# Will this change to a Trainium2 kernel pass its check?

The kernel runs 3 model parts in a row (switch, bloom560, glmedge) on the 8 cores of one Trainium2 chip. It is written with Tile and Bass and kept as a source tree under src/, which a build step joins into one file. The check builds it, runs it in the instruction-level simulator with the race detector on, and compares the outputs with a reference. The source before the change passes.

## The change

~~~diff
--- a/src/bloom560/load.py
+++ b/src/bloom560/load.py
@@ -1,5 +1,3 @@
-from src.common import columns
-from src.common.kernel import src
 def load_qkv(k, zeros):
     st, a, ins = k.stream, k.a, k.ins
     k.pool.wait(k.nc.sync, zeros)
@@ -8,16 +6,6 @@
         st.load(a.wraw2, a.wraw2[:, i, :, :], w[0:768, :].rearrange("(p k) c -> p k c", p=128))
         st.load(a.wext2, a.wext2[0:42, i, :, :], w[768:1020, :].rearrange("(p k) c -> p k c", p=42))
         st.load(a.wext2, a.wext2[42:43, i, 0:4, :], w[1020:1024, :].rearrange("(p k) c -> p k c", p=1))
-    for ext, name in ((a.gx2, "bloom560_g_a"), (a.bx2, "bloom560_b_a")):
-        columns.direct(k, ext, name, 6, first=768, rows=42)
-        st.load(ext, ext[42:43, 0:4], ins[name][1020:1024].rearrange("(p k) -> p k", p=1))
-def load_vectors(k):
-    st, a, ins = k.stream, k.a, k.ins
-    for tile, name in ((a.ga2, "bloom560_g_a"), (a.ba2, "bloom560_b_a")):
-        columns.direct(k, tile, name, 6)
-    for tile, name in ((a.gm2, "bloom560_g_m"), (a.bm2, "bloom560_b_m")):
-        columns.direct(k, tile, name, 8)
-    st.load(a.slope2, a.slope2[:], src(ins["bloom560_slope"], 0, (0, 128), (1, 2)))
 def load_out_projection(k, halves):
     w = k.ins["bloom560_w_o"][:, :].rearrange("(k p) c -> p k c", p=128)
     for h in halves:
--- a/src/bloom560/outproj.py
+++ b/src/bloom560/outproj.py
@@ -1,5 +1,6 @@
 from src.bloom560.config import EPS, KT
 from src.common.arena import BF
+from src.common.columns import eight
 from src.common.kernel import ACTF, ALU
 from src.common.warm import warm
 HALVES = ((0, 512), (512, 1024))
@@ -43,7 +44,7 @@
             last = nc.tensor.transpose(zt[:, i, :], a.z3[:, t::KT], a.ident[:])
         pe.wait(eng, pe(last))
         for i, t in enumerate(tiles):
-            out, g, b = a.h3t[:, t, :], a.gm2f[:, t : t + 1], a.bm2f[:, t : t + 1]
+            out, g, b = a.h3t[:, t, :], eight(a, "bloom560_g_m", t), eight(a, "bloom560_b_m", t)
             if eng is s:
                 ready[t] = act, act(s.activation(out, zt[:, i, :], ACTF.Identity, bias=b, scale=g))
             else:
--- a/src/bloom560/plan.py
+++ b/src/bloom560/plan.py
@@ -17,8 +17,7 @@
     **stack(A0 + 38_944, ("y1b", [1024], BF), ("brow2", [2, 1024], BF), end=A0 + 45_088),
     **stack(
         A0 + 47_136,
-        ("slope2", [2], BF), ("ga2", [6], BF), ("ba2", [6], BF), ("gx2", [6], BF), ("bx2", [6], BF), ("ga2f", [6], F32), ("gx2f", [6], F32),
-        ("gm2", [8], BF), ("bm2", [8], BF), ("gm2f", [8], F32), ("bm2f", [8], F32), ("negm2", [16], F32), ("rec2", [8], F32), ("bias2", [4], F32), ("st2", [4, 6], F32), ("mv2", [2], F32), ("shift2", [1], F32), end=A0 + 48_160,
+        ("colv", [64], F32), ("ba2", [6], BF), ("bx2", [6], BF), ("negm2", [16], F32), ("rec2", [8], F32), ("bias2", [4], F32), ("st2", [4, 6], F32), ("mv2", [2], F32), ("shift2", [1], F32), end=A0 + 48_160,
     ),
 }
 
--- a/src/bloom560/prepare.py
+++ b/src/bloom560/prepare.py
@@ -4,8 +4,7 @@
 from src.common.kernel import ACTF, ALU
 def zero(k):
     a, g = k.a, k.nc.gpsimd
-    for tile in (a.gx2, a.bx2):
-        g.memset(tile[:], 0.0)
+    g.memset(a.six[:, 1024:], 0.0)
     return k.pool(g.memset(a.wext2[:, :, 4:6, :], 0.0))
 def pad(k):
     a, v = k.a, k.nc.vector
@@ -17,28 +16,23 @@
     a, g, v, s, pool, dve, act = k.a, k.nc.gpsimd, k.nc.vector, k.nc.scalar, k.pool, k.dve, k.act
     ints = a.alibi2[:, 1, :].bitcast(a.counti.dtype)
     pool.wait(v, pool(g.iota(ints, pattern=[[1, 1024]], base=-896, channel_multiplier=-1)))
-    dve.wait(v, dve(v.tensor_scalar_mul(a.alibi2[:, 0, :], ints, a.slope2[:, 0:1])))
+    dve.wait(v, dve(v.tensor_scalar_mul(a.alibi2[:, 0, :], ints, columns.slope(a, 0))))
     yield
-    scaled = dve(v.tensor_scalar_mul(a.alibi2[:, 1, :], ints, a.slope2[:, 1:2]))
+    scaled = dve(v.tensor_scalar_mul(a.alibi2[:, 1, :], ints, columns.slope(a, 1)))
     yield
     dve.wait(g, scaled)
     for h in range(2):
         out = a.alibi2[:, h, :]
         last = g.affine_select(out=out, in_=out, pattern=[[-1, 1024]], compare_op=ALU.is_ge, fill=-BIG, base=896, channel_multiplier=1)
     pool(last)
-    for f, b in ((a.ga2f, a.ga2), (a.gx2f, a.gx2), (a.gm2f, a.gm2)):
-        v.tensor_copy(f[:], b[:])
-    cast = dve(v.tensor_copy(a.bm2f[:], a.bm2[:]))
-    dve.wait(s, cast)
-    dve.wait(v, cast)
     scaled = None
     for t in range(KIN + 1):
         if scaled is not None:
             act.wait(v, scaled)
             out = a.wqkv2[0:43, t - 1, :, :]
-            dve(v.scalar_tensor_tensor(out, a.wext2[0:43, :, t - 1, :], a.gx2f[0:43, t - 1 : t], out, op0=ALU.mult, op1=ALU.add))
+            dve(v.scalar_tensor_tensor(out, a.wext2[0:43, :, t - 1, :], columns.ext(a, "bloom560_g_a", t - 1), out, op0=ALU.mult, op1=ALU.add))
         if t < KIN:
-            scaled = act(s.activation(a.wqkv2[:, t, :, :], a.wraw2[:, :, t, :], ACTF.Copy, scale=a.ga2f[:, t : t + 1]))
+            scaled = act(s.activation(a.wqkv2[:, t, :, :], a.wraw2[:, :, t, :], ACTF.Copy, scale=columns.six(a, "bloom560_g_a", t)))
         yield
 def biases(k):
     nc, a, v, pe, dve = k.nc, k.a, k.nc.vector, k.pe, k.dve
--- a/src/bloom560/sections.py
+++ b/src/bloom560/sections.py
@@ -42,10 +42,9 @@
     with section(
         k, "bloom_mlp",
         pe="ps zeros ones brow2 ident y0b got2 wo2 z3 h3t hid2 y1b " + " ".join(f"wd2_{i}" for i in range(8)),
-        act="ps zeros mv2 shift2 z3 h3t gm2f bm2f hid2 cols r3 gate3",
-        dve="g3 g3f w3u",
+        act="ps zeros mv2 shift2 z3 h3t hid2 cols r3 gate3",
+        dve="w3u colv",
     ):
-        gain = glm_load.load_gain(k)
         touch(k, pe="wo2 wu2_0 wu2_3 wu2_6 wu2_2 wu2_7 wd2_0 wd2_1", act="hid2", dve="z3 h3t")
         rest(k, "mix2")
         late = load.load_down(k, range(5, 8))
@@ -53,7 +52,7 @@
         warm(k, 2, 4)
         ticks = outproj.project(k)
         k.pe.wait(nc.sync, ticks[-1])
-        loaded = glm_load.load_gate_up(k) | {"g": gain}
+        loaded = glm_load.load_gate_up(k)
         ready = outproj.norm(k, ticks)
         glm_front.own_rows(k)
         finished(k, k.dve, "own3")
@@ -66,11 +65,11 @@
         fold.multiply("gate")
         finished(k, k.act, "w3g")
         fold.multiply("up")
-        finished(k, k.act, "g3f", "w3u")
+        finished(k, k.act, "w3u")
         fold.add("gate", range(8))
         done = mlp.down(k, gelu, late)
         warm(k, 3, 10)
         glm_front.scale(k, glm_front.round_rows(k, done, lambda: fold.add("up", range(4))))
-        finished(k, k.dve, *"ps st2 mv2 shift2 z3 h3t gm2f bm2f junk3 r3 strip3 w3g z4".split())
+        finished(k, k.dve, *"ps st2 mv2 shift2 z3 h3t junk3 r3 strip3 w3g z4".split())
         fold.add("up", range(4, 8))
 
--- a/src/common/columns.py
+++ b/src/common/columns.py
@@ -1,15 +1,53 @@
 from src.common.arena import BF
+SIXES, EIGHTS = ("bloom560_g_a", "bloom560_b_a", "switch_g_m"), ("bloom560_g_m", "bloom560_b_m", "glmedge_g_m", "glmedge_g_m")
+EXT, EIGHT, SLOPE = 18, 30, 62
 QUADS, ROWS = "bloom560_b_up", ("bloom560_b_q", "bloom560_b_k", "bloom560_b_v")
 AT = {QUADS: 0} | {name: 32 + i for i, name in enumerate(ROWS)}
 NT = 32 + len(ROWS)
-def direct(k, tile, name, n, first=0, rows=128):
-    vec = k.ins[name][:]
-    return k.stream.load(tile, tile[0:rows, 0:n], vec[first : first + rows * n].rearrange("(p c) -> p c", c=n))
-def load_turned(k):
-    a, st, ins = k.a, k.stream, k.ins
+def load_gain(k):
+    return k.stream.load(k.a.garow, k.a.garow[0:1, :], k.ins["switch_g_a"][:].unsqueeze(0))
+def turn_gain(k, out):
+    for i in range(6):
+        last = k.nc.tensor.matmul(out[:, i : i + 1], k.a.garow[0:1, i::6], k.a.ident[0:1, 0:1], start=True, stop=True)
+    return k.pe(last)
+def load_rows(k):
+    a, st, ins, got = k.a, k.stream, k.ins, []
+    for i, name in enumerate(SIXES):
+        vec = ins[name][:]
+        got.append(st.load(a.six, a.six[i : i + 1, 0 : vec.shape[0]], vec.unsqueeze(0)))
+    for i, name in enumerate(EIGHTS[:2]):
+        got.append(st.load(a.eight, a.eight[i : i + 1, :], ins[name][:].unsqueeze(0)))
+    got.append(st.load(a.eight, a.eight[2:4, :], ins["glmedge_g_m"][:].rearrange("(h f) -> h f", h=2)))
+    got.append(st.load(a.sloperow, a.sloperow[0:1, :], ins["bloom560_slope"][:].unsqueeze(0)))
     for i, name in enumerate(ROWS):
         st.load(a.vrows, a.vrows[i : i + 1, :], ins[name][:].unsqueeze(0))
     st.load(a.vquads, a.vquads[0:8, :], ins[QUADS][:].rearrange("(c f) -> c f", c=8))
+    return got
+def columns(k, out):
+    a, nc, v, ident = k.a, k.nc, k.nc.vector, k.a.ident
+    put = lambda at, rows, x, m=128: nc.tensor.matmul(out[0:m, at : at + rows], x, ident[0:rows, 0:rows], start=True, stop=True)
+    for i in range(6):
+        put(3 * i, 3, a.six[0:3, i:768:6])
+        put(EXT + 2 * i, 2, a.six[0:2, 768 + i : 768 + i + 6 * 42 + 1 : 6], 43)
+    for i in range(8):
+        put(EIGHT + 4 * i, 4, a.eight[0:4, i::8])
+    k.pe.wait(v, k.pe(nc.tensor.matmul(out[:, SLOPE : SLOPE + 2], a.ones[0:1, :], a.sloperow[0:1, :], start=True, stop=True)))
+    v.tensor_copy(a.colv[:, 0:EXT], out[:, 0:EXT])
+    v.tensor_copy(a.colv[0:43, EXT:EIGHT], out[0:43, EXT:EIGHT])
+    v.tensor_copy(a.ba2[:], out[:, 1:EXT:3])
+    v.tensor_copy(a.bx2[0:43, :], out[0:43, EXT + 1 : EIGHT : 2])
+    return k.dve(v.tensor_copy(a.colv[:, EIGHT:], out[:, EIGHT : SLOPE + 2]))
+def six(a, name, i):
+    at = 3 * i + SIXES.index(name)
+    return a.colv[:, at : at + 1]
+def ext(a, name, i):
+    at = EXT + 2 * i + SIXES.index(name)
+    return a.colv[0:43, at : at + 1]
+def eight(a, name, i, half=0):
+    at = EIGHT + 4 * i + EIGHTS.index(name) + half
+    return a.colv[:, at : at + 1]
+def slope(a, head):
+    return a.colv[:, SLOPE + head : SLOPE + head + 1]
 def turn(k, out):
     a, t, n, out = k.a, k.nc.tensor, len(ROWS), out.bitcast(BF)
     for i in range(4):
--- a/src/common/constants.py
+++ b/src/common/constants.py
@@ -1,12 +1,11 @@
-import concourse.bass as bass
-from src.common.arena import BF, C0, F32, stack
+from src.common.arena import BF, C0, F32, I32, stack
 from src.common.columns import NT
 from src.common.kernel import ALU
 PLAN = stack(
     C0,
     ("vrows", [128], BF), ("vquads", [512], BF),
     ("cols", [NT], F32),
-    ("ga1", [6], BF), ("gm1", [6], BF), ("ga1f", [6], F32), ("gm1f", [6], F32),
+    ("ga1f", [6], F32), ("index", [1], I32), ("sloperow", [2], BF),
     ("ident", [128], BF),
     ("flip", [128], BF),
     ("below", [128], BF),
@@ -14,22 +13,28 @@
     ("ones", [128], BF),
     ("zeros", [512], BF),
     ("same16", [16], BF),
-    ("side", [4], F32),
-    ("sides", [2], F32),
+    ("side", [2], F32),
 )
-ALL = "side ident flip below blocks ones zeros count pos16 counti"
+ALL = "side ident flip below blocks ones zeros count pos16 counti row16 same16 owner"
 def ramp(k, tile, fill, compare, pattern, base=0, step=1):
     return k.nc.gpsimd.affine_select(out=tile, in_=tile, pattern=pattern, compare_op=compare, fill=fill, base=base, channel_multiplier=step)
 def begin(k):
     a, g, pool = k.a, k.nc.gpsimd, k.pool
+    numbers(k, pool(g.iota(a.counti[:, 252:253], pattern=[[0, 1]], base=0, channel_multiplier=1)))
     g.memset(a.zeros[:], 0.0)
     g.memset(a.side[:], 1.0)
     pool.wait(g, pool(g.memset(a.ident[:], 0.0)))
     ramp(k, a.ident[:], 1.0, ALU.not_equal, [[-1, 128]])
-    for i in range(3):
-        base, step = (-64, 1) if i == 1 else (63, -1)
+    for i in range(2):
+        base, step = (-64, 1) if i else (63, -1)
         last = ramp(k, a.side[:, i : i + 1], 0.0, ALU.is_ge, [[0, 1]], base=base, step=step)
     return pool(last)
+def numbers(k, counted):
+    a, v, dve = k.a, k.nc.vector, k.dve
+    k.pool.wait(v, counted)
+    v.tensor_scalar(a.counti[:, 253:254], a.counti[:, 252:253], 15, None, op0=ALU.bitwise_and)
+    dve.wait(v, dve(v.tensor_scalar(a.counti[:, 254:255], a.counti[:, 252:253], 2, 7, op0=ALU.logical_shift_right, op1=ALU.bitwise_and)))
+    dve(v.tensor_copy(a.row16[:, 0:2], a.counti[:, 253:255]))
 def build(k):
     a, g, pool = k.a, k.nc.gpsimd, k.pool
     for tile in (a.flip, a.below, a.blocks):
@@ -44,14 +49,7 @@
     pool.wait(g, pool(g.tensor_copy(a.count[:], a.counti[:])))
     pool.wait(g, pool(g.iota(a.counti[:, 0:32], pattern=[[16, 2], [1, 16]], base=0, channel_multiplier=0)))
     pool.wait(g, pool(g.tensor_copy(a.pos16[:].rearrange("p a j -> p (a j)"), a.counti[:, 0:32])))
-    return pool(g.iota(a.counti[:, 0:1], pattern=[[0, 1]], base=0, channel_multiplier=1))
-def sides(k, early):
-    k.pool.wait(k.nc.vector, early)
-    return k.dve(k.nc.vector.tensor_copy(k.a.sides[:], k.a.side[:, bass.ds(k.half, 2)]))
-def build_rows(k):
-    a, v, dve = k.a, k.nc.vector, k.dve
-    dve.wait(v, dve(v.tensor_scalar(a.counti[:, 0:1], a.counti[:, 0:1], 15, None, op0=ALU.bitwise_and)))
-    dve.wait(v, dve(v.tensor_copy(a.row16[:, 0:1], a.counti[:, 0:1])))
-    v.tensor_scalar(a.same16[:], a.count[:, 0:16], a.row16[:, 0:1], None, op0=ALU.is_equal)
-    return dve(v.tensor_scalar(a.row16[:, 1:2], a.row16[:, 0:1], 16.0, None, op0=ALU.add))
+    g.tensor_scalar(a.same16[:], a.count[:, 0:16], a.row16[:, 0:1], None, op0=ALU.is_equal)
+    pool.wait(g, pool(g.tensor_scalar(a.owner[:], a.count[:, 0:8].unsqueeze(2).broadcast_to([128, 8, 16]), a.row16[:, 1:2], None, op0=ALU.is_equal)))
+    return pool(g.tensor_scalar(a.row16[:, 1:2], a.row16[:, 0:1], 16.0, None, op0=ALU.add))
 
--- a/src/common/kernel.py
+++ b/src/common/kernel.py
@@ -1,5 +1,6 @@
 import concourse.bass as bass
 from concourse import mybir
+from src.common.arena import I32
 from src.common.order import Counter
 from src.common.stream import Stream
 ALU, ACTF, AX = mybir.AluOpType, mybir.ActivationFunctionType, mybir.AxisListType
@@ -11,14 +12,11 @@
         self.stream = Stream(tc)
         self.pool, self.pe = Counter(tc, "pool", nc.gpsimd), Counter(tc, "pe", nc.tensor)
         self.act, self.dve = Counter(tc, "act", nc.scalar), Counter(tc, "dve", nc.vector)
-        self.pid = nc.vector.partition_id()
-        self.half = self.pid % 2
-        self.half_t = nc.tensor.partition_id() % 2
-    def find_half(self):
-        self.half_s = self.nc.scalar.partition_id() % 2
-    def find_index(self):
-        self.pid_sp = self.nc.sync.partition_id()
-        self.half_sp = self.pid_sp % 2
+    def load_index(self):
+        return self.stream.load(self.a.index, self.a.index[0:1, 0:1], self.nc.partition_id_tensor[0:1, 0:1].bitcast(I32))
+    def find(self, engine, ticket):
+        engine.wait_ge(*ticket)
+        return engine.value_load(self.a.index[0:1, 0:1], min_val=0, max_val=7)
 def src(ap, offset, *dims):
     return bass.AP(ap, offset, [list(d) for d in dims])
 def chain(nc, out, pairs):
--- a/src/glmedge/load.py
+++ b/src/glmedge/load.py
@@ -1,6 +1,3 @@
-def load_gain(k):
-    st, a, g = k.stream, k.a, k.ins["glmedge_g_m"]
-    return [st.load(a.g3, a.g3[:, h, :], g[1024 * h : 1024 * h + 1024].rearrange("(p k) -> p k", p=128)) for h in range(2)]
 def load_gate_up(k):
     st, a, got = k.stream, k.a, {}
     for name, tile in (("gate", a.w3g), ("up", a.w3u)):
--- a/src/glmedge/mlp.py
+++ b/src/glmedge/mlp.py
@@ -1,4 +1,5 @@
 from src.common.arena import BF
+from src.common.columns import eight
 from src.common.kernel import ACTF, ALU
 from src.common.order import finished
 from src.common.stream import landed
@@ -7,14 +8,11 @@
 class Fold:
     def __init__(self, k, loaded):
         self.k, self.loaded, self.ticks = k, loaded, {}
-        landed(k.nc.vector, *loaded["g"])
-        self.gain = k.dve(k.nc.vector.tensor_copy(k.a.g3f[:], k.a.g3[:]))
     def multiply(self, name):
         k, s = self.k, self.k.nc.scalar
-        k.dve.wait(s, self.gain)
         landed(s, self.loaded[name][0])
         w = k.a.w3g if name == "gate" else k.a.w3u
-        self.ticks[name] = [k.act(s.activation(w[:, 0, t, :], w[:, 0, t, :], ACTF.Copy, scale=k.a.g3f[:, 0, t : t + 1])) for t in range(KT)]
+        self.ticks[name] = [k.act(s.activation(w[:, 0, t, :], w[:, 0, t, :], ACTF.Copy, scale=eight(k.a, "glmedge_g_m", t))) for t in range(KT)]
     def add(self, name, tiles):
         k, v = self.k, self.k.nc.vector
         if 0 in tiles:
@@ -22,7 +20,7 @@
         w = k.a.w3g if name == "gate" else k.a.w3u
         for t in tiles:
             k.act.wait(v, self.ticks[name][t])
-            last = v.scalar_tensor_tensor(w[:, 0, t, :], w[:, 1, t, :], k.a.g3f[:, 1, t : t + 1], w[:, 0, t, :], op0=ALU.mult, op1=ALU.add)
+            last = v.scalar_tensor_tensor(w[:, 0, t, :], w[:, 1, t, :], eight(k.a, "glmedge_g_m", t, 1), w[:, 0, t, :], op0=ALU.mult, op1=ALU.add)
         k.dve(last)
 def turn(k):
     nc, a, act = k.nc, k.a, k.act
--- a/src/glmedge/plan.py
+++ b/src/glmedge/plan.py
@@ -9,7 +9,7 @@
     **stack(A0 + 45_088, ("x4n", [1024], BF)),
     **stack(
         A0 + 38_400,
-        ("own3", [128], BF), ("r3", [2], F32), ("g3", [2, 8], BF), ("g3f", [2, 8], F32),
+        ("own3", [128], BF), ("r3", [2], F32),
         end=A0 + 38_944,
     ),
     **stack(A0 + 48_160, ("strip3", [240], BF)),
--- a/src/schedule.py
+++ b/src/schedule.py
@@ -13,8 +13,8 @@
         exchange(k, [(a.got1[:], a.mix1[:])], rearrange=HEADS)
         switch.dispatch(k)
         exchange(k, [(a.sent_in[:], a.sent[:])], rearrange=ROWS, sizes=dict(j=16))
+        switch.expert(k)
         flag = read_flag(k)
-        switch.expert(k)
         exchange(k, [(a.back_in[:], a.back[:])], rearrange=ROWS, sizes=dict(j=16))
         fallback(k, flag)
         bloom.begin(k)
--- a/src/switch/experts.py
+++ b/src/switch/experts.py
@@ -1,3 +1,4 @@
+from src.common.columns import six
 from src.common.kernel import ACTF, ALU, chain
 from src.switch.config import FT, KT, SLOTS
 from src.switch.outproj import WIDE
@@ -12,7 +13,7 @@
         eng, c = (nc.scalar, k.act) if on_act else (nc.vector, k.dve)
         pe.wait(eng, pe(last))
         for t in tiles:
-            scale = a.gm1f[:, t : t + 1]
+            scale = six(a, "switch_g_m", t)
             ins = nc.scalar.activation(a.hc[:, t, :], outs[t], ACTF.Copy, scale=scale) if on_act else nc.vector.tensor_scalar_mul(a.hc[:, t, :], outs[t], scale)
             ticks.append((c, c(ins)))
     return ticks
--- a/src/switch/fallback.py
+++ b/src/switch/fallback.py
@@ -1,5 +1,6 @@
 import concourse.bass as bass
 from src.common.arena import BF
+from src.common.columns import six
 from src.common.kernel import ACTF, ALU, chain
 from src.switch.config import E, FT, KT
 from src.switch.outproj import WIDE
@@ -9,7 +10,7 @@
     for t in range(KT):
         nc.tensor.transpose(turned[:, 128 * t : 128 * t + 128], a.h1[:, t::KT], a.ident[:])
     for t in range(KT):
-        nc.vector.tensor_scalar_mul(a.ft[:, t, :], turned[:, 128 * t : 128 * t + 128], a.gm1f[:, t : t + 1])
+        nc.vector.tensor_scalar_mul(a.ft[:, t, :], turned[:, 128 * t : 128 * t + 128], six(a, "switch_g_m", t))
     nc.vector.memset(a.facc[:], 0.0)
 def part(k, e, m):
     nc, a, ins, out = k.nc, k.a, k.ins, k.a.bank(3)
@@ -21,7 +22,7 @@
         chain(nc, out[:, 128 * i : 128 * i + 128], ((a.fw[:, i, t, :], a.ft[:, t, :]) for t in range(KT)))
     nc.scalar.activation(a.frelu[:], out[:, 0:128], ACTF.Relu)
     nc.vector.tensor_tensor(a.fhid[:], a.frelu[:], out[:, 128:256], op=ALU.mult)
-    nc.vector.tensor_copy(a.fgate[:], a.gownf[:, bass.ds(e, 1)])
+    nc.vector.tensor_copy(a.fgate[:], a.gown[:, bass.ds(e, 1)])
     for lo, hi in WIDE:
         y = a.ps[:, 2048 + lo : 2048 + hi]
         nc.tensor.matmul(y, a.fhid[:], a.fd[:, lo:hi], start=True, stop=True)
--- a/src/switch/front.py
+++ b/src/switch/front.py
@@ -3,11 +3,9 @@
 from src.common.norm import mean_square
 from src.switch.config import D, EPS, KT
 TURNED = (0, 4, 5)
-def load_x(k, j):
-    half, i = j // 2, 2 * (j % 2)
-    x = k.ins["switch_x"][512 * half : 512 * half + 512, :].rearrange("(p i) f -> p i f", i=4)
-    ticket = k.stream.load(k.a.x1all, k.a.x1all[:, 2 * j : 2 * j + 2, :], x[:, i : i + 2, :])
-    return {2 * j: ticket, 2 * j + 1: ticket}
+def load_x(k, n):
+    x = k.ins["switch_x"][512 * n : 512 * n + 512, :].rearrange("(p i) f -> p i f", i=4)
+    return dict.fromkeys(range(4 * n, 4 * n + 4), k.stream.load(k.a.x1all, k.a.x1all[:, 4 * n : 4 * n + 4, :], x))
 class Tokens:
     def __init__(self, k, got):
         self.k, self.got, self.ticks = k, got, {}
--- a/src/switch/plan.py
+++ b/src/switch/plan.py
@@ -4,7 +4,7 @@
 N0 = WU2 + 37_376
 PLAN = {
     **stack(E0, ("w_e_gate", [6, 1536], BF), ("w_e_up", [6, 1536], BF), ("w_e_down", [12, 768], BF), end=WU2),
-    **stack(N0, ("w_raw", [3, 6, 192], BF)),
+    **stack(N0, ("w_raw", [3, 6, 192], BF), ("six", [1032], BF), ("eight", [1024], BF), end=N0 + 11_520),
     **stack(N0 + 11_520, ("wo1", [8, 768], BF), end=WU2 + 65_536),
     **stack(WU2 + 28_672, ("xo", [768], BF)),
     **stack(WU2 + 30_720, ("bias_a", [1920], BF), ("bias_b", [1408], BF), end=N0),
@@ -19,6 +19,7 @@
         ("sent_in", [2, 768], BF), ("back_in", [2, 768], BF),
     ),
     **stack(WU2 + 21_504, ("junk_v", [768], BF), ("junk_s", [768], BF)),
+    **stack(WU2 + 16_384, ("garow", [768], BF)),
     **stack(
         A0,
         ("h1", [768], BF), ("sent", [2, 768], BF), ("hc", [6, SLOTS], BF), ("hid1", [12, 192], BF), ("eo", [2, 768], BF),
@@ -40,7 +41,7 @@
     ("pos16", [2, 16], F32),
     ("row16", [2], F32),
     ("counti", [256], I32),
-    ("gown", [8], BF), ("gownf", [8], F32), ("gall", [8, 8], BF), ("mown", [8], BF), ("mall", [8, 8], BF), ("sums", [8], F32), ("mine", [8], BF), ("core", [1], F32), ("owner", [8, 16], BF), ("split", [8, 8], BF),
+    ("gown", [8], BF), ("gall", [8, 8], BF), ("mown", [8], BF), ("mall", [8, 8], BF), ("sums", [8], F32), ("mine", [8], BF), ("owner", [8, 16], BF), ("split", [8, 8], BF),
     ("rank", [8], F32), ("val", [2, 2], F32), ("nrow", [2], F32), ("nrowb", [2], BF), ("cnt", [64], F32), ("selg", [2, 128], BF), ("ncmax", [12], F32), ("flag", [2], I32), end=WU2 + 65_536,
 )
 
--- a/src/switch/qkv.py
+++ b/src/switch/qkv.py
@@ -7,11 +7,17 @@
 def tiles(half, back=False):
     x = half.rearrange("p (t u) -> p t u", t=4)
     return (x[:, :, ::-1] if back else x).rearrange("p t (q i) -> p t q i", i=4)
-def load_w(k, names):
+def load_w(k):
     a, ins = k.a, k.ins
-    return {m: k.stream.load(a.w_raw, a.w_raw[:, m, :, :], ins[f"switch_w_{'qkv'[m]}"][:, :].rearrange("(p k) c -> p k c", p=128)) for m in names}
+    return {m: k.stream.load(a.w_raw, a.w_raw[:, m, :, :], ins[f"switch_w_{'qkv'[m]}"][:, :].rearrange("(p k) c -> p k c", p=128)) for m in (K, Q, V)}
+def own_first(k, got, half):
+    g, w, ticks = k.nc.gpsimd, k.a.w_raw, {}
+    for m in (K, Q, V):
+        g.wait_ge(*got[m])
+        ticks[m] = k.pool(g.tensor_copy(w[:, m, :, 0:64], w[:, m, :, bass.ds(half * 128, 64)]))
+    return ticks
 def heads(k, m, t):
-    return k.a.w_raw[:, m, t, bass.ds(k.half_t * 64, 128)]
+    return k.a.w_raw[:, m, t, 0:128]
 def project(k, m, n, tokens):
     nc, a = k.nc, k.a
     for t in range(KT):
@@ -31,9 +37,9 @@
 def own(k, n, ready):
     cols = slice(512 * n, 512 * n + 512)
     ready[0].wait(k.nc.vector, ready[1])
-    return k.dve(k.nc.vector.tensor_scalar_mul(k.a.qa1[:, cols], k.a.qf1[:, cols], k.a.sides[:, 0:1]))
+    return k.dve(k.nc.vector.tensor_scalar_mul(k.a.qa1[:, cols], k.a.qf1[:, cols], k.a.side[:, 0:1]))
 def shared(k):
-    return k.dve(k.nc.vector.tensor_scalar_mul(k.a.qb1[:], k.a.qf1[:, bass.ds(k.half * 512, 512)], k.a.sides[:, 1:2]))
+    return k.dve(k.nc.vector.tensor_scalar_mul(k.a.qb1[:], k.a.qf1[:, bass.ds(k.half * 512, 512)], k.a.side[:, 1:2]))
 VALUES = (2, 5)
 def project_v(k, n, tokens, parts):
     nc, a = k.nc, k.a
@@ -47,8 +53,5 @@
     a, s = k.a, k.nc.scalar
     k.pe.wait(s, projected)
     k.pool.wait(s, ones)
-    v = a.bank(VALUES[n]).rearrange("p (i c) -> p i c", i=4)
-    for head, at in ((0, k.half_s * 64), (1, 64 - k.half_s * 64)):
-        last = s.copy(a.v1[:, 4 * n : 4 * n + 4, head, 0:64], v[:, :, bass.ds(at, 64)])
-    return k.act(last)
+    return k.act(s.copy(a.v1[:, 4 * n : 4 * n + 4, :, 0:64], a.bank(VALUES[n]).rearrange("p (i h c) -> p i h c", i=4, h=2)))
 
--- a/src/switch/route.py
+++ b/src/switch/route.py
@@ -10,14 +10,10 @@
 def masks(k):
     nc, a, v, dve, ps = k.nc, k.a, k.nc.vector, k.dve, k.a.bank(7)
     warm(k, 6, 1)
-    v.tensor_copy(a.gownf[:], a.gown[:])
-    v.tensor_scalar(a.mall[:], a.gall[:], 0.0, None, op0=ALU.not_equal)
-    dve.wait(v, dve(v.tensor_scalar(a.counti[:, 1:2], a.counti[:, 0:1], 2, 7, op0=ALU.logical_shift_right, op1=ALU.bitwise_and)))
-    v.tensor_copy(a.core[:], a.counti[:, 1:2])
     v.tensor_scalar(a.mown[:], a.gown[:], 0.0, None, op0=ALU.not_equal)
+    dve.wait(v, dve(v.tensor_scalar(a.mall[:], a.gall[:], 0.0, None, op0=ALU.not_equal)))
     dve.wait(v, dve(v.tensor_reduce(a.sums[:], a.mall[:].rearrange("p i c -> p c i"), axis=AX.X, op=ALU.add)))
     v.tensor_copy(a.mine[:, 0:1], a.sums[:, bass.ds(k.pid, 1)])
-    dve.wait(v, dve(v.tensor_scalar(a.owner[:], a.count[:, 0:8].unsqueeze(2).broadcast_to([128, 8, 16]), a.core[:], None, op0=ALU.is_equal)))
     dve.wait(nc.tensor, dve(v.tensor_tensor(a.split[:], a.owner[:, :, 0:8], a.sums[:].unsqueeze(1).broadcast_to([128, 8, 8]), op=ALU.mult)))
     nc.tensor.matmul(ps[:, 0:8], a.below[:], a.mown[:], start=True, stop=True)
     nc.tensor.matmul(ps[:, 16:17], a.owner[:].rearrange("p d j -> p (d j)"), a.mine[:, 0:1], start=True, stop=True)
@@ -39,8 +35,7 @@
         last = v.tensor_tensor(sel, wide(a.rank[:]), pos, op=ALU.is_equal)
     dve(last)
     pe.wait(v, before)
-    v.tensor_copy(a.nrow[:, 1:2], ps[:, 17:18])
-    overflow(k)
+    dve(v.tensor_copy(a.nrow[:, 1:2], ps[:, 17:18]))
 def gated(k):
     a, v = k.a, k.nc.vector
     for h in range(2):
@@ -59,6 +54,7 @@
 def overflow(k):
     a, v, dve = k.a, k.nc.vector, k.dve
     one = lambda i: a.ncmax[0:1, i : i + 1]
+    dve.wait(v, dve.n)
     v.tensor_reduce(one(9), a.cnt[0:1, :], axis=AX.X, op=ALU.max)
     dve.wait(v, dve(v.tensor_reduce(a.ncmax[0:1, 0:8], a.cnt[0:1, :].rearrange("p (r c) -> p c r", c=8), axis=AX.X, op=ALU.add)))
     dve.wait(v, dve(v.tensor_reduce(one(8), a.ncmax[0:1, 0:8], axis=AX.X, op=ALU.max)))
@@ -66,6 +62,7 @@
     dve.wait(v, dve(v.tensor_scalar(one(9), one(9), float(WINDOW), None, op0=ALU.is_gt)))
     dve.wait(v, dve(v.tensor_tensor(one(10), one(8), one(9), op=ALU.max)))
     dve(v.tensor_copy(a.flag[0:1, 0:1], one(10)))
+    yield
 def turn(k, ready):
     nc, a, v = k.nc, k.a, k.nc.vector
     bank = a.bank(7, dtype=BF)
--- a/src/switch/sections.py
+++ b/src/switch/sections.py
@@ -1,51 +1,52 @@
+from itertools import chain
 from src.bloom560 import load as bloom_load
 from src.bloom560 import prepare
 from src.common import columns, constants
 from src.common.norm import LN_EXP
 from src.common.order import finished, section
-from src.common.stream import landed, rest, resume
+from src.common.stream import rest, resume
 from src.common.warm import touch, warm
 from src.switch import attention, experts, front, load, outproj, qkv, route
 def attend(k):
     nc, a = k.nc, k.a
     with section(
         k, "switch_attention",
-        pe="ps ident zeros x1all h1t w_raw qa1 qb1 k1 p1 pt1 v1 nat1 flip",
+        pe="ps ident zeros garow x1all h1t w_raw qa1 qb1 k1 p1 pt1 v1 nat1 flip",
         act="ps x1all junk_s r1 ga1f h1t qf1 k1 v1 s1 negm1 p1 pt1 mix1",
-        dve="ps ga1 ga1f x1all junk_v r1 h1t side sides k1 qf1 qa1 qb1 bias_a bias_b s1 negm1 pt1 rec1 nat1 mix1",
-        pool=constants.ALL + " gx2 bx2 wext2 v1 mix1",
+        dve="ps counti row16 ga1f x1all junk_v r1 h1t side k1 qf1 qa1 qb1 bias_a bias_b s1 negm1 pt1 rec1 nat1 mix1",
+        pool=constants.ALL + " w_raw six wext2 v1 mix1",
     ):
         nc.scalar.preload_act_table_set(LN_EXP)
-        k.find_half()
         first = constants.begin(k)
         k.pool.wait(nc.tensor, first)
         warm(k, 3, 10)
-        got_x = front.load_x(k, 0) | front.load_x(k, 1)
-        got_c = columns.direct(k, a.ga1, "switch_g_a", 6)
-        got_x |= front.load_x(k, 2)
-        got_w = qkv.load_w(k, (qkv.K,))
-        got_x |= front.load_x(k, 3)
-        got_w |= qkv.load_w(k, (qkv.Q, qkv.V))
+        got_i = k.load_index()
+        got_x = front.load_x(k, 0)
+        got_g = columns.load_gain(k)
+        got_x |= front.load_x(k, 1)
+        got_w = qkv.load_w(k)
+        k.pid, k.pid_sp = k.find(nc.vector, got_i), k.find(nc.sync, got_i)
+        k.half, k.half_s, k.half_sp = k.pid % 2, k.find(nc.scalar, got_i) % 2, k.pid_sp % 2
+        got_w = qkv.own_first(k, got_w, k.find(nc.gpsimd, got_i) % 2)
         x = front.Tokens(k, got_x)
-        sides = constants.sides(k, first)
         for i in range(4):
             x.square(i)
             if i % 2:
                 x.rstd(i // 2)
-        nc.vector.wait_ge(*got_c)
-        gain = k.dve(nc.vector.tensor_copy(a.ga1f[:], a.ga1[:]))
+        nc.tensor.wait_ge(*got_g)
+        k.pe.wait(nc.vector, columns.turn_gain(k, a.bank(1)))
+        gain = k.dve(nc.vector.tensor_copy(a.ga1f[:], a.bank(1)[:, 0:6]))
         k.dve.wait(nc.scalar, gain)
         for i in range(4):
             x.scale(i)
             if i % 2:
                 x.turn(i // 2)
-        k.find_index()
         got_b = load.load_bias(k)
         load.load_out_projection(k)
         load.load_own_tokens(k)
         route.load_gates(k)
-        columns.direct(k, a.gm1, "switch_g_m", 6)
         load.load_expert(k, "gate")
+        got_v = columns.load_rows(k)
         load.load_expert(k, "up")
         x.square(4)
         k.dve.wait(nc.vector, gain)
@@ -54,9 +55,9 @@
         x.rstd(2)
         x.out(0, 0)
         x.out(0, 2)
-        landed(nc.tensor, got_w[qkv.K])
+        k.pool.wait(nc.tensor, got_w[qkv.K])
         first_k = qkv.project(k, qkv.K, 0, x)
-        landed(nc.tensor, got_w[qkv.Q])
+        k.pool.wait(nc.tensor, got_w[qkv.Q])
         first_q = qkv.project(k, qkv.Q, 0, x)
         x.square(6)
         x.square(7)
@@ -70,18 +71,16 @@
         late = constants.build(k)
         zeros = k.pool(nc.gpsimd.memset(a.mix1[:], 0.0))
         bloom_load.load_qkv(k, prepare.zero(k))
-        bloom_load.load_vectors(k)
-        columns.load_turned(k)
         bloom_load.load_up(k, (0,))
         keys = [qkv.keys(k, 0, first_k, on_act=True)]
         for b in range(3):
             x.out(1, b)
-        landed(nc.tensor, got_w[qkv.V])
+        k.pool.wait(nc.tensor, got_w[qkv.V])
         keys[0][0].wait(nc.tensor, keys[0][1])
         qkv.project_v(k, 0, x, range(2))
         second_k = qkv.project(k, qkv.K, 1, x)
         queries = qkv.queries(k, 0, first_q, on_act=True)
-        k.dve.wait(nc.vector, sides)
+        k.pool.wait(nc.vector, first)
         own = qkv.own(k, 0, queries)
         first_v = qkv.project_v(k, 0, x, range(2, 4))
         keys.append(qkv.keys(k, 1, second_k, on_act=True))
@@ -98,44 +97,45 @@
         k, "switch_dispatch",
         pe="ps ident selg compact xo got1 wo1 sel h1 zeros below mown owner mine ones split blocks nrowb",
         act="ps zeros junk_s rr h1",
-        dve="ps gown gownf mown rank sel pos16 selg gall mall sums mine core owner split nrow nrowb cnt ncmax row16 same16 counti gm1 gm1f val compact count comb expand h1 rr",
+        dve="ps gown mown rank sel pos16 selg gall mall sums mine owner split nrow nrowb cnt row16 val compact count comb expand h1 rr",
     ):
         rest(k, "mix1")
         bloom_load.load_up(k, (1,))
         bloom_load.load_out_projection(k, (0,))
         route.masks(k)
         route.sender(k)
-        finished(k, k.dve, "flag")
         outproj.begin(k)
         touch(k, pe="wo1", act="sent", dve="h1", bank=6, spare=5)
         warm(k, 6, 2)
-        constants.build_rows(k)
-        route.gated(k)
-        k.dve(k.nc.vector.tensor_copy(a.gm1f[:], a.gm1[:]))
-        ready = route.receiver(k)
         outproj.select(k, outproj.project(k))
         finished(k, k.act, "sent")
         finished(k, k.dve, "sent")
         resume(k)
-        route.turn(k, ready)
-        warm(k, 6, 8)
+        warm(k, 6, 10)
+        route.gated(k)
+        route.turn(k, route.receiver(k))
 def expert(k):
     nc, a = k.nc, k.a
     with section(
         k, "switch_experts",
-        pe="ps sent_in compact hc w_e_gate w_e_up hid1 w_e_down expand eo zeros",
-        act="ps zeros gm1f hc relu1 eo back wraw2 ga2f wqkv2",
-        dve="ps gm1f hc relu1 hid1 eo back alibi2 slope2 ga2 gx2 gm2 bm2 ga2f gx2f gm2f bm2f wqkv2 wext2",
+        pe="ps six eight sloperow ones ident sent_in compact hc w_e_gate w_e_up hid1 w_e_down expand eo zeros",
+        act="ps zeros colv hc relu1 eo back wraw2 wqkv2",
+        dve="ps colv ba2 bx2 cnt ncmax flag hc relu1 hid1 eo back alibi2 wqkv2 wext2",
         pool="hid1 alibi2",
     ):
         touch(k, pe="compact", act="hc relu1", dve="hid1", spare=5)
-        warm(k, 6, 5)
+        columned = columns.columns(k, a.bank(7))
+        warm(k, 6, 2)
+        for engine in (nc.scalar, nc.vector, nc.tensor):
+            k.dve.wait(engine, columned)
         tail = k.pool(nc.gpsimd.memset(a.hid1[:, :, experts.SLOTS :], 0.0))
         got_down = load.load_expert(k, "down")
         bloom_load.load_out_projection(k, (1,))
-        bloom_load.load_up(k, (3, 4, 5, 6))
+        bloom_load.load_up(k, (3, 4))
+        k.pe.wait(nc.sync, k.pe.n)
+        bloom_load.load_up(k, (5, 6))
         ready = experts.compaction(k)
-        aside = prepare.alongside(k)
+        aside = chain(prepare.alongside(k), route.overflow(k))
         hid = experts.gate_up(k, ready, aside)
         for _ in aside:
             pass
~~~

## Review

The diff makes expert(k) in src/switch/sections.py build colv, ba2 and bx2 in bank 7 through columns.columns, then run compaction and gate_up. In the hunk of src/switch/experts.py the scale now comes from six. Which banks do compaction and gate_up write, which engine reads each one, and where is aside advanced?

~~~text
$ cat -n src/switch/experts.py | sed -n '1,70p'
1	from src.common.kernel import ACTF, ALU, chain
2	from src.switch.config import FT, KT, SLOTS
3	from src.switch.outproj import WIDE
4	def compaction(k):
5	    nc, a, pe = k.nc, k.a, k.pe
6	    ticks = []
7	    for bank, tiles in ((2, (0, 1)), (3, (2, 3)), (4, (4,)), (7, (5,))):
8	        outs = {t: a.bank(bank)[:, 256 * (t % 2) : 256 * (t % 2) + SLOTS] for t in tiles}
9	        for t in tiles:
10	            last = chain(nc, outs[t], ((a.sent_in[:, h, t::KT], a.compact[:, h, 0:SLOTS]) for h in range(2)))
11	        on_act = bank in (2, 4)
12	        eng, c = (nc.scalar, k.act) if on_act else (nc.vector, k.dve)
13	        pe.wait(eng, pe(last))
14	        for t in tiles:
15	            scale = a.gm1f[:, t : t + 1]
16	            ins = nc.scalar.activation(a.hc[:, t, :], outs[t], ACTF.Copy, scale=scale) if on_act else nc.vector.tensor_scalar_mul(a.hc[:, t, :], outs[t], scale)
17	            ticks.append((c, c(ins)))
18	    return ticks
19	def gate_up(k, ready, aside):
20	    nc, a, pe, dve, v, s = k.nc, k.a, k.pe, k.dve, k.nc.vector, k.nc.scalar
21	    ticks = []
22	    def arriving():
23	        for t, (c, tick) in enumerate(ready):
24	            c.wait(nc.tensor, tick)
25	            yield a.w_e_gate[:, t, 0::FT], a.hc[:, t, :]
26	    for m in range(FT):
27	        out, cols = a.bank((6, 5, 4, 7)[m % 4]), slice(m, None, FT)
28	        if m >= 4:
29	            dve.wait(nc.tensor, ticks[m - 4])
30	        if m:
31	            chain(nc, out[:, 0:SLOTS], ((a.w_e_gate[:, t, cols], a.hc[:, t, :]) for t in range(KT)))
32	        else:
33	            for t, (w, x) in enumerate(arriving()):
34	                nc.tensor.matmul(out[:, 0:SLOTS], w, x, start=t == 0, stop=t == KT - 1)
35	        tick = pe(chain(nc, out[:, 256 : 256 + SLOTS], ((a.w_e_up[:, t, cols], a.hc[:, t, :]) for t in range(KT))))
36	        pe.wait(s, tick)
37	        if m >= 2:
38	            dve.wait(s, ticks[m - 2])
39	        k.act.wait(v, k.act(s.activation(a.relu1[:, m % 2, :], out[:, 0:SLOTS], ACTF.Relu)))
40	        ticks.append(dve(v.tensor_tensor(a.hid1[:, m, 0:SLOTS], a.relu1[:, m % 2, :], out[:, 256 : 256 + SLOTS], op=ALU.mult)))
41	        next(aside, None)
42	    return ticks
43	def down(k, hid, zeros, got):
44	    nc, a, pe = k.nc, k.a, k.pe
45	    k.pool.wait(nc.tensor, zeros)
46	    done = []
47	    for (lo, hi), low, high in zip(WIDE, (2, 3), (4, 7)):
48	        first, second = a.bank(low)[:, 0 : hi - lo], a.bank(high)[:, 0 : hi - lo]
49	        for m in range(FT):
50	            k.dve.wait(nc.tensor, hid[m])
51	            if lo == 0 and m % 4 == 0:
52	                nc.tensor.wait_ge(*got[m // 4])
53	            last = nc.tensor.matmul(first, a.hid1[:, m, 0:128], a.w_e_down[:, m, lo:hi], start=m == 0, stop=m == FT - 1)
54	        pe.wait(nc.scalar, pe(last))
55	        done.append((k.act, k.act(nc.scalar.copy(a.eo[:, 0, lo:hi], first))))
56	        for m in range(FT):
57	            part = second[64 * (m % 2) : 64 * (m % 2) + 64, :]
58	            last = nc.tensor.matmul(part, a.hid1[:, m, 128:192], a.w_e_down[:, m, lo:hi], start=m < 2, stop=m >= FT - 2)
59	        pe.wait(nc.vector, pe(last))
60	        done.append((k.dve, k.dve(nc.vector.tensor_copy(a.eo[:, 1, lo:hi], second))))
61	    return done
62	def expand(k, hid, done):
63	    nc, a, pe, dve = k.nc, k.a, k.pe, k.dve
64	    dve.wait(nc.tensor, hid[FT - 1])
65	    for (lo, hi), ready, banks in zip(WIDE, (done[:2], done[2:]), ((5, 6), (3, 3))):
66	        for c, tick in ready:
67	            c.wait(nc.tensor, tick)
68	        for h in range(2):
69	            out = a.bank(banks[h])[:, (hi - lo) * h * (lo > 0) : (hi - lo) * (h * (lo > 0) + 1)]
70	            last = chain(nc, out, ((a.expand[:, s, h, :], a.eo[:, s, lo:hi]) for s in range(2)))
~~~

Compaction writes banks 2, 3, 4 and 7, lines 7 to 16; Act reads banks 2 and 4, vector the others; gate_up advances aside at line 41 after each m. Open hazards: row16 and counti between pool and vector, six and eight placement and overwrite, index waits, the bank 7 reuse, late flag. What orders pool after vector in src/common/constants.py, begin and build?

~~~text
$ cat -n src/common/constants.py | sed -n '1,60p'
1	import concourse.bass as bass
2	from src.common.arena import BF, C0, F32, stack
3	from src.common.columns import NT
4	from src.common.kernel import ALU
5	PLAN = stack(
6	    C0,
7	    ("vrows", [128], BF), ("vquads", [512], BF),
8	    ("cols", [NT], F32),
9	    ("ga1", [6], BF), ("gm1", [6], BF), ("ga1f", [6], F32), ("gm1f", [6], F32),
10	    ("ident", [128], BF),
11	    ("flip", [128], BF),
12	    ("below", [128], BF),
13	    ("blocks", [128], BF),
14	    ("ones", [128], BF),
15	    ("zeros", [512], BF),
16	    ("same16", [16], BF),
17	    ("side", [4], F32),
18	    ("sides", [2], F32),
19	)
20	ALL = "side ident flip below blocks ones zeros count pos16 counti"
21	def ramp(k, tile, fill, compare, pattern, base=0, step=1):
22	    return k.nc.gpsimd.affine_select(out=tile, in_=tile, pattern=pattern, compare_op=compare, fill=fill, base=base, channel_multiplier=step)
23	def begin(k):
24	    a, g, pool = k.a, k.nc.gpsimd, k.pool
25	    g.memset(a.zeros[:], 0.0)
26	    g.memset(a.side[:], 1.0)
27	    pool.wait(g, pool(g.memset(a.ident[:], 0.0)))
28	    ramp(k, a.ident[:], 1.0, ALU.not_equal, [[-1, 128]])
29	    for i in range(3):
30	        base, step = (-64, 1) if i == 1 else (63, -1)
31	        last = ramp(k, a.side[:, i : i + 1], 0.0, ALU.is_ge, [[0, 1]], base=base, step=step)
32	    return pool(last)
33	def build(k):
34	    a, g, pool = k.a, k.nc.gpsimd, k.pool
35	    for tile in (a.flip, a.below, a.blocks):
36	        g.memset(tile[:], 0.0)
37	    early = pool(g.memset(a.ones[:], 1.0))
38	    pool.wait(g, early)
39	    ramp(k, a.flip[:], 1.0, ALU.not_equal, [[1, 128]], base=-127)
40	    ramp(k, a.below[:], 1.0, ALU.is_ge, [[-1, 128]])
41	    ramp(k, a.blocks[:], 0.0625, ALU.is_ge, [[-16, 8], [0, 16]])
42	    g.iota(a.counti[:, 0:192], pattern=[[1, 192]], base=0, channel_multiplier=0)
43	    pool.wait(g, pool(g.iota(a.counti[:, 192:256], pattern=[[1, 64]], base=128, channel_multiplier=0)))
44	    pool.wait(g, pool(g.tensor_copy(a.count[:], a.counti[:])))
45	    pool.wait(g, pool(g.iota(a.counti[:, 0:32], pattern=[[16, 2], [1, 16]], base=0, channel_multiplier=0)))
46	    pool.wait(g, pool(g.tensor_copy(a.pos16[:].rearrange("p a j -> p (a j)"), a.counti[:, 0:32])))
47	    return pool(g.iota(a.counti[:, 0:1], pattern=[[0, 1]], base=0, channel_multiplier=1))
48	def sides(k, early):
49	    k.pool.wait(k.nc.vector, early)
50	    return k.dve(k.nc.vector.tensor_copy(k.a.sides[:], k.a.side[:, bass.ds(k.half, 2)]))
51	def build_rows(k):
52	    a, v, dve = k.a, k.nc.vector, k.dve
53	    dve.wait(v, dve(v.tensor_scalar(a.counti[:, 0:1], a.counti[:, 0:1], 15, None, op0=ALU.bitwise_and)))
54	    dve.wait(v, dve(v.tensor_copy(a.row16[:, 0:1], a.counti[:, 0:1])))
55	    v.tensor_scalar(a.same16[:], a.count[:, 0:16], a.row16[:, 0:1], None, op0=ALU.is_equal)
56	    return dve(v.tensor_scalar(a.row16[:, 1:2], a.row16[:, 0:1], 16.0, None, op0=ALU.add))
~~~

The diff's load_rows, load_index and own_first depend on tickets of k.stream, and sections.py uses rest, resume and finished. How does src/common/stream.py give semaphores and counts to loads, which queue issues them, and what do a ticket wait, rest and resume do about reuse?

~~~text
$ cat -n src/common/stream.py | sed -n '1,70p'
1	RING = 8
2	class Stream:
3	    def __init__(self, tc):
4	        self.queue = tc.nc.sync
5	        self.ring = [tc.alloc_semaphore(f"load{i}") for i in range(RING)]
6	        self.next, self.counts, self.done = 0, [0] * RING, {}
7	    def reset(self):
8	        self.counts, self.done = [0] * RING, {}
9	    def load(self, tensor, out, in_):
10	        i = self.next
11	        self.next = (i + 1) % RING
12	        sem = self.ring[i]
13	        if self.counts[i]:
14	            self.queue.wait_ge(sem, self.counts[i])
15	        self.queue.dma_start(out=out, in_=in_).then_inc(sem, 16)
16	        self.counts[i] += 16
17	        self.done.setdefault((sem, self.counts[i]), []).append(tensor[:])
18	        return sem, self.counts[i]
19	def landed(engine, *tickets):
20	    for sem, count in tickets:
21	        engine.wait_ge(sem, count)
22	def rest(k, name):
23	    k.stream.load(getattr(k.a, name), k.a.first_column(name)[0:1, :], k.ins["bloom560_b_o"][0:1].unsqueeze(0))
24	def resume(k):
25	    k.act.wait(k.stream.queue, k.act.n)
26	    k.dve.wait(k.stream.queue, k.dve.n)
~~~

The hunk of src/switch/sections.py changes the tile names per engine in section and drops the finished call for flag; order.py is imported there. What do section, finished and Counter in src/common/order.py do with these names?

~~~text
$ cat -n src/common/order.py | sed -n '1,80p'
1	from contextlib import contextmanager
2	class Counter:
3	    def __init__(self, tc, name, engine):
4	        self.sem, self.engine, self.n = tc.alloc_semaphore(name), engine, 0
5	        self.seen = {}
6	    def __call__(self, ins, by=1):
7	        ins.then_inc(self.sem, by)
8	        self.n += by
9	        return self.n
10	    def wait(self, engine, tick):
11	        if tick > self.seen.get(engine, 0):
12	            engine.wait_ge(self.sem, tick)
13	            self.seen[engine] = tick
14	    def reset(self):
15	        self.n, self.seen = 0, {}
16	def finished(k, counter, *names):
17	    k.early.setdefault((counter.sem, counter.n), []).extend(getattr(k.a, x)[:] for x in names)
18	@contextmanager
19	def section(k, name, **uses):
20	    counters = dict(pe=k.pe, act=k.act, dve=k.dve, pool=k.pool)
21	    for c in counters.values():
22	        c.reset()
23	    k.stream.reset()
24	    k.early, done = {}, {}
25	    with k.tc.tile_critical(name=name, done=done):
26	        yield
27	        for which, names in uses.items():
28	            c = counters[which]
29	            assert c.n, (name, which)
30	            done.setdefault((c.sem, c.n), []).extend(getattr(k.a, x)[:] for x in names.split())
31	        for key, tensors in (*k.early.items(), *k.stream.done.items()):
32	            done.setdefault(key, []).extend(tensors)
~~~

No pool instruction in begin or build waits for vector: build lines 42 to 47 rewrite counti, and after the diff build also reads row16 written by vector in numbers. Section lists name the tiles released at the last tick of an engine. Does a vector wait on gpsimd stand ahead of build in attend, and how does dispatch continue?

~~~text
$ cat -n src/switch/sections.py | sed -n '44,123p'
44	        load.load_out_projection(k)
45	        load.load_own_tokens(k)
46	        route.load_gates(k)
47	        columns.direct(k, a.gm1, "switch_g_m", 6)
48	        load.load_expert(k, "gate")
49	        load.load_expert(k, "up")
50	        x.square(4)
51	        k.dve.wait(nc.vector, gain)
52	        x.out(0, 1)
53	        x.square(5)
54	        x.rstd(2)
55	        x.out(0, 0)
56	        x.out(0, 2)
57	        landed(nc.tensor, got_w[qkv.K])
58	        first_k = qkv.project(k, qkv.K, 0, x)
59	        landed(nc.tensor, got_w[qkv.Q])
60	        first_q = qkv.project(k, qkv.Q, 0, x)
61	        x.square(6)
62	        x.square(7)
63	        x.rstd(3)
64	        for i in range(4, 8):
65	            x.scale(i)
66	            if i % 2:
67	                x.turn(i // 2)
68	        k.dve.wait(nc.gpsimd, k.dve.n)
69	        ones = k.pool(nc.gpsimd.memset(a.v1[:, :, :, 64:65], 1.0))
70	        late = constants.build(k)
71	        zeros = k.pool(nc.gpsimd.memset(a.mix1[:], 0.0))
72	        bloom_load.load_qkv(k, prepare.zero(k))
73	        bloom_load.load_vectors(k)
74	        columns.load_turned(k)
75	        bloom_load.load_up(k, (0,))
76	        keys = [qkv.keys(k, 0, first_k, on_act=True)]
77	        for b in range(3):
78	            x.out(1, b)
79	        landed(nc.tensor, got_w[qkv.V])
80	        keys[0][0].wait(nc.tensor, keys[0][1])
81	        qkv.project_v(k, 0, x, range(2))
82	        second_k = qkv.project(k, qkv.K, 1, x)
83	        queries = qkv.queries(k, 0, first_q, on_act=True)
84	        k.dve.wait(nc.vector, sides)
85	        own = qkv.own(k, 0, queries)
86	        first_v = qkv.project_v(k, 0, x, range(2, 4))
87	        keys.append(qkv.keys(k, 1, second_k, on_act=True))
88	        first_v = qkv.values(k, 0, first_v, ones)
89	        for ticket in got_b:
90	            nc.vector.wait_ge(*ticket)
91	        k.pool.wait(nc.vector, zeros)
92	        k.pool.wait(nc.scalar, zeros)
93	        k.pool.wait(nc.tensor, late)
94	        attention.Attention(k, x, ones, {0: [*keys, (k.dve, own)], 1: [(k.act, first_v)]}).run()
95	def dispatch(k):
96	    a = k.a
97	    with section(
98	        k, "switch_dispatch",
99	        pe="ps ident selg compact xo got1 wo1 sel h1 zeros below mown owner mine ones split blocks nrowb",
100	        act="ps zeros junk_s rr h1",
101	        dve="ps gown gownf mown rank sel pos16 selg gall mall sums mine core owner split nrow nrowb cnt ncmax row16 same16 counti gm1 gm1f val compact count comb expand h1 rr",
102	    ):
103	        rest(k, "mix1")
104	        bloom_load.load_up(k, (1,))
105	        bloom_load.load_out_projection(k, (0,))
106	        route.masks(k)
107	        route.sender(k)
108	        finished(k, k.dve, "flag")
109	        outproj.begin(k)
110	        touch(k, pe="wo1", act="sent", dve="h1", bank=6, spare=5)
111	        warm(k, 6, 2)
112	        constants.build_rows(k)
113	        route.gated(k)
114	        k.dve(k.nc.vector.tensor_copy(a.gm1f[:], a.gm1[:]))
115	        ready = route.receiver(k)
116	        outproj.select(k, outproj.project(k))
117	        finished(k, k.act, "sent")
118	        finished(k, k.dve, "sent")
119	        resume(k)
120	        route.turn(k, ready)
121	        warm(k, 6, 8)
122	def expert(k):
123	    nc, a = k.nc, k.a
~~~

Line 68 of sections.py makes gpsimd wait for the vector count before build at line 70, so the row16 and counti hazard closes. Still open are placements: garow at WU2+16384, six and eight from N0+6912, colv at A0+47136. Which switch tiles share those bytes in src/switch/plan.py, and which must be shown to start after the last read?

~~~text
$ cat -n src/switch/plan.py | sed -n '1,60p'
1	from src.common.arena import A0, BF, F32, I32, WD2, WU2, stack
2	from src.switch.config import SLOTS
3	E0 = WD2
4	N0 = WU2 + 37_376
5	PLAN = {
6	    **stack(E0, ("w_e_gate", [6, 1536], BF), ("w_e_up", [6, 1536], BF), ("w_e_down", [12, 768], BF), end=WU2),
7	    **stack(N0, ("w_raw", [3, 6, 192], BF)),
8	    **stack(N0 + 11_520, ("wo1", [8, 768], BF), end=WU2 + 65_536),
9	    **stack(WU2 + 28_672, ("xo", [768], BF)),
10	    **stack(WU2 + 30_720, ("bias_a", [1920], BF), ("bias_b", [1408], BF), end=N0),
11	    **stack(A0, ("x1all", [8, 768], BF), ("h1t", [6, 1024], BF)),
12	    **stack(A0, ("s1", [2, 1024], F32), ("p1", [2, 1024], BF), ("nat1", [4, 64], BF)),
13	    **stack(WU2 + 24_576, ("pt1", [2, 1024], BF)),
14	    **stack(A0 + 45_088, ("qf1", [1024], BF), end=A0 + 48_160),
15	    **stack(A0 + 24_576, ("qa1", [1024], BF), ("k1", [1024], BF), ("v1", [8, 2, 65], BF), ("qb1", [512], BF), ("mix1", [8, 128], BF), ("got1", [8, 128], BF)),
16	    **stack(
17	        A0 + 35_872,
18	        ("sel", [2, 128], BF), ("comb", [2, 128], BF), ("compact", [2, 256], BF), ("expand", [2, 2, 128], BF),
19	        ("sent_in", [2, 768], BF), ("back_in", [2, 768], BF),
20	    ),
21	    **stack(WU2 + 21_504, ("junk_v", [768], BF), ("junk_s", [768], BF)),
22	    **stack(
23	        A0,
24	        ("h1", [768], BF), ("sent", [2, 768], BF), ("hc", [6, SLOTS], BF), ("hid1", [12, 192], BF), ("eo", [2, 768], BF),
25	        ("back", [2, 768], BF), ("relu1", [2, SLOTS], F32), end=A0 + 22_016,
26	    ),
27	    **stack(
28	        A0 + 48_160,
29	        ("r1", [8], F32), ("negm1", [12], F32), ("rec1", [4], F32), ("rr", [2], F32), end=A0 + 48_640,
30	    ),
31	}
32	FALLBACK = stack(
33	    A0 + 18_912,
34	    ("ft", [6, 128], BF), ("facc", [768], F32), ("fw", [2, 6, 128], BF), ("fd", [768], BF), ("frelu", [128], F32),
35	    ("fhid", [128], BF), ("fgate", [1], F32), ("fterm", [2, 768], BF), end=A0 + 35_872,
36	)
37	ROUTE = stack(
38	    WU2 + 61_184,
39	    ("count", [256], F32),
40	    ("pos16", [2, 16], F32),
41	    ("row16", [2], F32),
42	    ("counti", [256], I32),
43	    ("gown", [8], BF), ("gownf", [8], F32), ("gall", [8, 8], BF), ("mown", [8], BF), ("mall", [8, 8], BF), ("sums", [8], F32), ("mine", [8], BF), ("core", [1], F32), ("owner", [8, 16], BF), ("split", [8, 8], BF),
44	    ("rank", [8], F32), ("val", [2, 2], F32), ("nrow", [2], F32), ("nrowb", [2], BF), ("cnt", [64], F32), ("selg", [2, 128], BF), ("ncmax", [12], F32), ("flag", [2], I32), end=WU2 + 65_536,
45	)
~~~

The same tiles may also collide with tiles of the later stages or with the common region. Which plan lines of src place stacks at WU2, N0, A0 and E0, and where do they define the wu2 chunks?

~~~text
$ grep -rnE 'stack\(|WU2|N0 |A0 =|C0 =|wext2|wraw2|wqkv2.*\[|half_t|half_s\b|find_half|find_index|pid' src
src/bloom560/sections.py:25:        pe="ps ident vrows vquads wraw2 ba2 wext2 bx2 wqkv2 zall2_0 zall2_1 vt2 qa2 qb2 k2 p2 pt2 v2 nat2 zeros",
src/bloom560/plan.py:1:from src.common.arena import A0, BF, F32, W0, WD2, WO2, WQ2, WU2, stack
src/bloom560/plan.py:4:    **{f"wu2_{c}": (WU2 + 8192 * c, [4096], BF) for c in range(8)},
src/bloom560/plan.py:5:    **stack(WO2, ("wo2", [8, 1024], BF)),
src/bloom560/plan.py:6:    **stack(WQ2, ("wraw2", [3, 6, 128], BF), ("wqkv2", [6, 3, 128], BF), end=A0),
src/bloom560/plan.py:7:    **stack(WU2 + 16_384, ("wext2", [3, 6, 128], BF), end=WU2 + 21_504),
src/bloom560/plan.py:8:    **stack(W0 + 40_960, ("s2", [2, 1024], F32), ("p2", [2, 1024], BF), ("pt2", [2, 1024], BF), end=W0 + 57_344),
src/bloom560/plan.py:9:    **stack(W0 + 57_344, ("alibi2", [2, 1024], F32), end=WU2),
src/bloom560/plan.py:10:    **stack(
src/bloom560/plan.py:15:    **stack(A0 + 22_016, ("zall2_0", [8, 6, 64], BF), ("zall2_1", [8, 6, 64], BF), ("mix2", [8, 128], BF), ("got2", [8, 128], BF)),
src/bloom560/plan.py:16:    **stack(A0 + 22_016, ("hid2", [32, 128], BF), ("h3t", [8, 128], BF), ("z3", [1024], BF)),
src/bloom560/plan.py:17:    **stack(A0 + 38_944, ("y1b", [1024], BF), ("brow2", [2, 1024], BF), end=A0 + 45_088),
src/bloom560/plan.py:18:    **stack(
src/bloom560/prepare.py:9:    return k.pool(g.memset(a.wext2[:, :, 4:6, :], 0.0))
src/bloom560/prepare.py:38:            out = a.wqkv2[0:43, t - 1, :, :]
src/bloom560/prepare.py:39:            dve(v.scalar_tensor_tensor(out, a.wext2[0:43, :, t - 1, :], a.gx2f[0:43, t - 1 : t], out, op0=ALU.mult, op1=ALU.add))
src/bloom560/prepare.py:41:            scaled = act(s.activation(a.wqkv2[:, t, :, :], a.wraw2[:, :, t, :], ACTF.Copy, scale=a.ga2f[:, t : t + 1]))
src/bloom560/prepare.py:52:            nc.tensor.matmul(out, a.wraw2[:, m, t, :], a.ba2[:, t : t + 1], start=t == 0, stop=False)
src/bloom560/prepare.py:54:            last = nc.tensor.matmul(out, a.wext2[0:43, m, t, :], a.bx2[0:43, t : t + 1], start=False, stop=t == KIN - 1)
src/bloom560/load.py:8:        st.load(a.wraw2, a.wraw2[:, i, :, :], w[0:768, :].rearrange("(p k) c -> p k c", p=128))
src/bloom560/load.py:9:        st.load(a.wext2, a.wext2[0:42, i, :, :], w[768:1020, :].rearrange("(p k) c -> p k c", p=42))
src/bloom560/load.py:10:        st.load(a.wext2, a.wext2[42:43, i, 0:4, :], w[1020:1024, :].rearrange("(p k) c -> p k c", p=1))
src/bloom560/qkv.py:15:            last = nc.tensor.matmul(bank.rearrange("p (b r j) -> p b r j", b=2, r=8), a.wqkv2[:, t, m, :], z[:, t, :, :, :], start=t == 0, stop=t == KIN - 1)
src/switch/sections.py:16:        pool=constants.ALL + " gx2 bx2 wext2 v1 mix1",
src/switch/sections.py:19:        k.find_half()
src/switch/sections.py:42:        k.find_index()
src/switch/sections.py:127:        act="ps zeros gm1f hc relu1 eo back wraw2 ga2f wqkv2",
src/switch/sections.py:128:        dve="ps gm1f hc relu1 hid1 eo back alibi2 slope2 ga2 gx2 gm2 bm2 ga2f gx2f gm2f bm2f wqkv2 wext2",
src/switch/route.py:9:    st.load(a.gown, a.gown[:], src(g, k.pid_sp * 256, (2048, 4), (8, 32), (1, 8)))
src/switch/route.py:19:    v.tensor_copy(a.mine[:, 0:1], a.sums[:, bass.ds(k.pid, 1)])
src/switch/plan.py:1:from src.common.arena import A0, BF, F32, I32, WD2, WU2, stack
src/switch/plan.py:4:N0 = WU2 + 37_376
src/switch/plan.py:6:    **stack(E0, ("w_e_gate", [6, 1536], BF), ("w_e_up", [6, 1536], BF), ("w_e_down", [12, 768], BF), end=WU2),
src/switch/plan.py:7:    **stack(N0, ("w_raw", [3, 6, 192], BF)),
src/switch/plan.py:8:    **stack(N0 + 11_520, ("wo1", [8, 768], BF), end=WU2 + 65_536),
src/switch/plan.py:9:    **stack(WU2 + 28_672, ("xo", [768], BF)),
src/switch/plan.py:10:    **stack(WU2 + 30_720, ("bias_a", [1920], BF), ("bias_b", [1408], BF), end=N0),
src/switch/plan.py:11:    **stack(A0, ("x1all", [8, 768], BF), ("h1t", [6, 1024], BF)),
src/switch/plan.py:12:    **stack(A0, ("s1", [2, 1024], F32), ("p1", [2, 1024], BF), ("nat1", [4, 64], BF)),
src/switch/plan.py:13:    **stack(WU2 + 24_576, ("pt1", [2, 1024], BF)),
(80 lines in all)
~~~

garow (1536 bytes at WU2+16384) shares bytes with wext2, but gpsimd waits at line 68 after the gain copy; six and eight (from WU2+44288, at most to their stack's end at N0+11520) lie in wu2_5, now loaded after the PE count. The dispatch order is open: which banks, tiles and waits do masks, sender, gated, receiver, overflow and turn use in src/switch/route.py?

~~~text
$ cat -n src/switch/route.py | sed -n '7,86p'
7	    g, st, a = k.ins["switch_gates"], k.stream, k.a
8	    st.load(a.gall, a.gall[:], g[:, :].rearrange("(p i) c -> p i c", i=8))
9	    st.load(a.gown, a.gown[:], src(g, k.pid_sp * 256, (2048, 4), (8, 32), (1, 8)))
10	def masks(k):
11	    nc, a, v, dve, ps = k.nc, k.a, k.nc.vector, k.dve, k.a.bank(7)
12	    warm(k, 6, 1)
13	    v.tensor_copy(a.gownf[:], a.gown[:])
14	    v.tensor_scalar(a.mall[:], a.gall[:], 0.0, None, op0=ALU.not_equal)
15	    dve.wait(v, dve(v.tensor_scalar(a.counti[:, 1:2], a.counti[:, 0:1], 2, 7, op0=ALU.logical_shift_right, op1=ALU.bitwise_and)))
16	    v.tensor_copy(a.core[:], a.counti[:, 1:2])
17	    v.tensor_scalar(a.mown[:], a.gown[:], 0.0, None, op0=ALU.not_equal)
18	    dve.wait(v, dve(v.tensor_reduce(a.sums[:], a.mall[:].rearrange("p i c -> p c i"), axis=AX.X, op=ALU.add)))
19	    v.tensor_copy(a.mine[:, 0:1], a.sums[:, bass.ds(k.pid, 1)])
20	    dve.wait(v, dve(v.tensor_scalar(a.owner[:], a.count[:, 0:8].unsqueeze(2).broadcast_to([128, 8, 16]), a.core[:], None, op0=ALU.is_equal)))
21	    dve.wait(nc.tensor, dve(v.tensor_tensor(a.split[:], a.owner[:, :, 0:8], a.sums[:].unsqueeze(1).broadcast_to([128, 8, 8]), op=ALU.mult)))
22	    nc.tensor.matmul(ps[:, 0:8], a.below[:], a.mown[:], start=True, stop=True)
23	    nc.tensor.matmul(ps[:, 16:17], a.owner[:].rearrange("p d j -> p (d j)"), a.mine[:, 0:1], start=True, stop=True)
24	    k.pe.wait(v, k.pe(nc.tensor.matmul(ps[0:1, 64:128], a.ones[:, 0:1], a.split[:].rearrange("p r c -> p (r c)"), start=True, stop=True)))
25	def sender(k):
26	    nc, a, v, dve, pe, ps = k.nc, k.a, k.nc.vector, k.dve, k.pe, k.a.bank(7)
27	    warm(k, 6, 3)
28	    dve(v.tensor_copy(a.nrowb[:, 0:1], ps[:, 16:17]))
29	    v.tensor_copy(a.nrow[:, 0:1], ps[:, 16:17])
30	    v.tensor_copy(a.cnt[0:1, :], ps[0:1, 64:128])
31	    ranks = dve(v.scalar_tensor_tensor(a.rank[:], ps[:, 0:8], 1.0, a.mown[:], op0=ALU.add, op1=ALU.mult))
32	    dve.wait(nc.tensor, ranks)
33	    before = pe(nc.tensor.matmul(ps[:, 17:18], a.blocks[:], a.nrowb[:, 0:1], start=True, stop=True))
34	    dve.wait(v, ranks)
35	    dve.wait(v, dve(v.tensor_scalar(a.rank[:], a.rank[:], -1.0, None, op0=ALU.add)))
36	    wide = lambda x: x.unsqueeze(2).broadcast_to([128, 8, 16])
37	    for h in range(2):
38	        sel, pos = a.sel[:, h, :].rearrange("p (c j) -> p c j", c=8), a.pos16[:, h, :].unsqueeze(1).broadcast_to([128, 8, 16])
39	        last = v.tensor_tensor(sel, wide(a.rank[:]), pos, op=ALU.is_equal)
40	    dve(last)
41	    pe.wait(v, before)
42	    v.tensor_copy(a.nrow[:, 1:2], ps[:, 17:18])
43	    overflow(k)
44	def gated(k):
45	    a, v = k.a, k.nc.vector
46	    for h in range(2):
47	        sel, selg = (x[:, h, :].rearrange("p (c j) -> p c j", c=8) for x in (a.sel, a.selg))
48	        last = v.tensor_tensor(selg, sel, a.gown[:].unsqueeze(2).broadcast_to([128, 8, 16]), op=ALU.mult)
49	    return k.dve(last)
50	def receiver(k):
51	    a, v, dve = k.a, k.nc.vector, k.dve
52	    dve.wait(v, dve.n)
53	    v.tensor_scalar(a.val[:, 0, :], a.row16[:], a.nrow[:, 0:1], None, op0=ALU.is_lt)
54	    dve.wait(v, dve(v.tensor_scalar(a.val[:, 1, :], a.row16[:], a.nrow[:, 1:2], 1.0, op0=ALU.add, op1=ALU.add)))
55	    dve.wait(v, dve(v.tensor_tensor(a.val[:, 0, :], a.val[:, 0, :], a.val[:, 1, :], op=ALU.mult)))
56	    dve.wait(v, dve(v.tensor_scalar(a.val[:, 0, :], a.val[:, 0, :], -1.0, None, op0=ALU.add)))
57	    v.tensor_scalar(a.compact[:, 0, :], a.count[:], a.val[:, 0, 0:1], None, op0=ALU.is_equal)
58	    return dve(v.tensor_scalar(a.compact[:, 1, :], a.count[:], a.val[:, 0, 1:2], None, op0=ALU.is_equal))
59	def overflow(k):
60	    a, v, dve = k.a, k.nc.vector, k.dve
61	    one = lambda i: a.ncmax[0:1, i : i + 1]
62	    v.tensor_reduce(one(9), a.cnt[0:1, :], axis=AX.X, op=ALU.max)
63	    dve.wait(v, dve(v.tensor_reduce(a.ncmax[0:1, 0:8], a.cnt[0:1, :].rearrange("p (r c) -> p c r", c=8), axis=AX.X, op=ALU.add)))
64	    dve.wait(v, dve(v.tensor_reduce(one(8), a.ncmax[0:1, 0:8], axis=AX.X, op=ALU.max)))
65	    dve.wait(v, dve(v.tensor_scalar(one(8), one(8), float(SLOTS), None, op0=ALU.is_gt)))
66	    dve.wait(v, dve(v.tensor_scalar(one(9), one(9), float(WINDOW), None, op0=ALU.is_gt)))
67	    dve.wait(v, dve(v.tensor_tensor(one(10), one(8), one(9), op=ALU.max)))
68	    dve(v.tensor_copy(a.flag[0:1, 0:1], one(10)))
69	def turn(k, ready):
70	    nc, a, v = k.nc, k.a, k.nc.vector
71	    bank = a.bank(7, dtype=BF)
72	    k.dve.wait(nc.tensor, ready)
73	    for h in range(2):
74	        nc.tensor.transpose(bank[:, 128 * h : 128 * h + 128], a.selg[:, h, :], a.ident[:])
75	        for s in range(2):
76	            last = nc.tensor.transpose(bank[:, 256 + 256 * s + 128 * h : 384 + 256 * s + 128 * h], a.compact[:, h, 128 * s : 128 * s + 128], a.ident[:])
77	    k.pe.wait(v, k.pe(last))
78	    v.tensor_copy(a.comb[:].rearrange("p h t -> p (h t)"), bank[:, 0:256])
79	    k.dve(v.tensor_copy(a.expand[:].rearrange("p s h t -> p (s h t)"), bank[:, 256:768]))
~~~

The diff moves gated and receiver behind project and select and behind resume in dispatch. Which banks do project and select of src/switch/outproj.py write, which engine reads them, and do they read sel, selg, compact or comb?

~~~text
$ cat -n src/switch/outproj.py | sed -n '1,75p'
1	from src.common.arena import BF
2	from src.common.kernel import ACTF, ALU
3	from src.common.norm import mean_square
4	from src.common.warm import warm
5	from src.switch.config import D, EPS
6	WIDE = ((0, 512), (512, 768))
7	def begin(k):
8	    for lo, hi in WIDE:
9	        k.nc.tensor.matmul(k.a.ps[:, lo:hi], k.a.ident[:], k.a.xo[:, lo:hi], start=True, stop=False)
10	def project(k):
11	    nc, a = k.nc, k.a
12	    ticks = []
13	    for lo, hi in WIDE:
14	        for r in range(8):
15	            last = nc.tensor.matmul(a.ps[:, lo:hi], a.got1[:, r, :], a.wo1[:, r, lo:hi], start=False, stop=r == 7)
16	        ticks.append(k.pe(last))
17	    return ticks
18	def select(k, ticks):
19	    nc, a, pe, act, dve = k.nc, k.a, k.pe, k.act, k.dve
20	    v, s = nc.vector, nc.scalar
21	    for i, (lo, hi) in enumerate(WIDE):
22	        pe.wait(s, ticks[i])
23	        squared = act(mean_square(nc, s, a.junk_s[:, lo:hi], a.ps[:, lo:hi], D, a.rr[:, i : i + 1]))
24	        if i == 0:
25	            act.wait(v, squared)
26	            first = dve(v.tensor_scalar(a.rr[:, 0:1], a.rr[:, 0:1], EPS, None, op0=ALU.add))
27	    act.wait(s, squared)
28	    dve.wait(s, first)
29	    act.wait(s, act(s.activation(a.rr[:, 1:2], a.rr[:, 1:2], ACTF.Ln, bias=a.rr[:, 0:1])))
30	    rstd = act(s.activation(a.rr[:, 0:1], a.rr[:, 1:2], ACTF.Exp, scale=-0.5))
31	    warm(k, 6, 6)
32	    act.wait(v, rstd)
33	    act.wait(s, rstd)
34	    wide = dve(v.tensor_scalar_mul(a.h1[:, 0:512], a.ps[:, 0:512], a.rr[:, 0:1]))
35	    act.wait(nc.tensor, act(s.activation(a.h1[:, 512:D], a.ps[:, 512:D], ACTF.Copy, scale=a.rr[:, 0:1])))
36	    for lo, hi in WIDE[::-1]:
37	        if lo == 0:
38	            dve.wait(nc.tensor, wide)
39	        for h, eng, c, copy in ((1, v, dve, v.tensor_copy), (0, s, act, s.copy)):
40	            rows = a.ps[:, 1024 * (h + 1) + lo : 1024 * (h + 1) + hi]
41	            pe.wait(eng, pe(nc.tensor.matmul(rows, a.sel[:, h, :], a.h1[:, lo:hi], start=True, stop=True)))
42	            c(copy(a.sent[:, h, lo:hi], rows))
~~~

gated runs after select, whose vector wait on rstd (line 32) follows Act's wait for first (line 28), a later tick than sel; receiver waits dve.n, and nrow is now ticked. Open: names the diff removes, flag ordering, and index readers. Which lines still use half_s, gm1f, sides, gownf or the removed functions?

~~~text
$ grep -rnE 'half_t|half_s|\.half\b|k\.pid|gm1f|gownf|\.sides|a\.core|build_rows|load_turned|columns\.|import.*columns|load_vectors|load_gain|[gb]m2f|g3f|read_flag|load_up\(|load_w\(' src
src/bloom560/sections.py:36:        load.load_up(k, (2, 7))
src/bloom560/sections.py:45:        act="ps zeros mv2 shift2 z3 h3t gm2f bm2f hid2 cols r3 gate3",
src/bloom560/sections.py:46:        dve="g3 g3f w3u",
src/bloom560/sections.py:48:        gain = glm_load.load_gain(k)
src/bloom560/sections.py:69:        finished(k, k.act, "g3f", "w3u")
src/bloom560/sections.py:74:        finished(k, k.dve, *"ps st2 mv2 shift2 z3 h3t gm2f bm2f junk3 r3 strip3 w3g z4".split())
src/bloom560/plan.py:21:        ("gm2", [8], BF), ("bm2", [8], BF), ("gm2f", [8], F32), ("bm2f", [8], F32), ("negm2", [16], F32), ("rec2", [8], F32), ("bias2", [4], F32), ("st2", [4, 6], F32), ("mv2", [2], F32), ("shift2", [1], F32), end=A0 + 48_160,
src/bloom560/outproj.py:46:            out, g, b = a.h3t[:, t, :], a.gm2f[:, t : t + 1], a.bm2f[:, t : t + 1]
src/bloom560/prepare.py:2:from src.common import columns
src/bloom560/prepare.py:29:    for f, b in ((a.ga2f, a.ga2), (a.gx2f, a.gx2), (a.gm2f, a.gm2)):
src/bloom560/prepare.py:31:    cast = dve(v.tensor_copy(a.bm2f[:], a.bm2[:]))
src/bloom560/prepare.py:45:    pe.wait(v, pe(columns.turn(k, a.bank(7))))
src/bloom560/prepare.py:46:    cols = dve(v.tensor_copy(a.cols[:], a.bank(7).bitcast(BF)[:, 0 : columns.NT]))
src/bloom560/prepare.py:57:    at = columns.AT["bloom560_b_q"]
src/bloom560/load.py:1:from src.common import columns
src/bloom560/load.py:12:        columns.direct(k, ext, name, 6, first=768, rows=42)
src/bloom560/load.py:14:def load_vectors(k):
src/bloom560/load.py:17:        columns.direct(k, tile, name, 6)
src/bloom560/load.py:19:        columns.direct(k, tile, name, 8)
src/bloom560/load.py:25:def load_up(k, chunks):
src/switch/experts.py:15:            scale = a.gm1f[:, t : t + 1]
src/switch/fallback.py:12:        nc.vector.tensor_scalar_mul(a.ft[:, t, :], turned[:, 128 * t : 128 * t + 128], a.gm1f[:, t : t + 1])
src/switch/fallback.py:24:    nc.vector.tensor_copy(a.fgate[:], a.gownf[:, bass.ds(e, 1)])
src/switch/fallback.py:37:def read_flag(k):
src/switch/sections.py:3:from src.common import columns, constants
src/switch/sections.py:24:        got_c = columns.direct(k, a.ga1, "switch_g_a", 6)
src/switch/sections.py:26:        got_w = qkv.load_w(k, (qkv.K,))
src/switch/sections.py:28:        got_w |= qkv.load_w(k, (qkv.Q, qkv.V))
src/switch/sections.py:30:        sides = constants.sides(k, first)
src/switch/sections.py:47:        columns.direct(k, a.gm1, "switch_g_m", 6)
src/switch/sections.py:73:        bloom_load.load_vectors(k)
src/switch/sections.py:74:        columns.load_turned(k)
src/switch/sections.py:75:        bloom_load.load_up(k, (0,))
src/switch/sections.py:101:        dve="ps gown gownf mown rank sel pos16 selg gall mall sums mine core owner split nrow nrowb cnt ncmax row16 same16 counti gm1 gm1f val compact count comb expand h1 rr",
src/switch/sections.py:104:        bloom_load.load_up(k, (1,))
src/switch/sections.py:112:        constants.build_rows(k)
src/switch/sections.py:114:        k.dve(k.nc.vector.tensor_copy(a.gm1f[:], a.gm1[:]))
src/switch/sections.py:127:        act="ps zeros gm1f hc relu1 eo back wraw2 ga2f wqkv2",
src/switch/sections.py:128:        dve="ps gm1f hc relu1 hid1 eo back alibi2 slope2 ga2 gx2 gm2 bm2 ga2f gx2f gm2f bm2f wqkv2 wext2",
src/switch/sections.py:136:        bloom_load.load_up(k, (3, 4, 5, 6))
(73 lines in all)
~~~

The hunks make gpsimd run tensor_scalar with is_equal, value_load run on four engines, and a SBUF word hold the core number through partition_id_tensor. Where do the definitions of value_load, partition_id_tensor, partition_id and tile_critical stand in lib?

~~~text
$ grep -rnE 'def value_load|partition_id_tensor|def partition_id|def tile_critical|def wait_ge|def values_load|num_registers|def alloc_register' lib/concourse
(library or docs, not printed)
~~~

The prepare.py import of columns stands at line 2, and wu2_2 and wu2_7 load only in src/bloom560/sections.py line 36. The 73 matches were cut at 40, so half_s readers stay unseen. How do read_flag and fallback read flag, gown and the gain, and with which waits?

~~~text
$ cat -n src/switch/fallback.py | sed -n '1,70p'
1	import concourse.bass as bass
2	from src.common.arena import BF
3	from src.common.kernel import ACTF, ALU, chain
4	from src.switch.config import E, FT, KT
5	from src.switch.outproj import WIDE
6	def tokens(k):
7	    nc, a = k.nc, k.a
8	    turned = a.bank(2, dtype=BF)[:, 0:768]
9	    for t in range(KT):
10	        nc.tensor.transpose(turned[:, 128 * t : 128 * t + 128], a.h1[:, t::KT], a.ident[:])
11	    for t in range(KT):
12	        nc.vector.tensor_scalar_mul(a.ft[:, t, :], turned[:, 128 * t : 128 * t + 128], a.gm1f[:, t : t + 1])
13	    nc.vector.memset(a.facc[:], 0.0)
14	def part(k, e, m):
15	    nc, a, ins, out = k.nc, k.a, k.ins, k.a.bank(3)
16	    columns = bass.ds(m * 128, 128)
17	    for i, name in enumerate(("gate", "up")):
18	        nc.sync.dma_start(out=a.fw[:, i, :, :], in_=ins[f"switch_w_{name}"][bass.ds(e, 1), :, columns].rearrange("e (p k) f -> p (e k) f", p=128))
19	    nc.sync.dma_start(out=a.fd[:], in_=ins["switch_w_down"][bass.ds(e, 1), columns, :].rearrange("e p f -> p (e f)"))
20	    for i in range(2):
21	        chain(nc, out[:, 128 * i : 128 * i + 128], ((a.fw[:, i, t, :], a.ft[:, t, :]) for t in range(KT)))
22	    nc.scalar.activation(a.frelu[:], out[:, 0:128], ACTF.Relu)
23	    nc.vector.tensor_tensor(a.fhid[:], a.frelu[:], out[:, 128:256], op=ALU.mult)
24	    nc.vector.tensor_copy(a.fgate[:], a.gownf[:, bass.ds(e, 1)])
25	    for lo, hi in WIDE:
26	        y = a.ps[:, 2048 + lo : 2048 + hi]
27	        nc.tensor.matmul(y, a.fhid[:], a.fd[:, lo:hi], start=True, stop=True)
28	        nc.vector.scalar_tensor_tensor(a.facc[:, lo:hi], y, a.fgate[:], a.facc[:, lo:hi], op0=ALU.mult, op1=ALU.add)
29	def add(k):
30	    nc, a = k.nc, k.a
31	    nc.vector.tensor_copy(a.fterm[:, 0, :], a.facc[:])
32	    nc.vector.tensor_tensor(a.fterm[:, 1, :], a.facc[:], a.fterm[:, 0, :], op=ALU.subtract)
33	    for i in range(2):
34	        for lo, hi in WIDE:
35	            nc.tensor.matmul(a.ps[:, lo:hi], a.ident[:], a.fterm[:, i, lo:hi], start=False, stop=i == 1, skip_group_check=True)
36	    nc.vector.memset(a.comb[:], 0.0)
37	def read_flag(k):
38	    return k.nc.values_load(k.a.flag[0:1, 0:1], min_val=0, max_val=1)
39	def fallback(k, flag):
40	    with k.tc.If(flag != 0, preferred_fallthrough_block=False):
41	        tokens(k)
42	        with k.tc.For_i(0, E, 1) as e, k.tc.For_i(0, FT, 1) as m:
43	            part(k, e, m)
44	        add(k)
~~~

The last lines showed read_flag as a plain values_load of flag and fallback without tickets of its own, reading gownf (gown after the diff) and the gain on vector; its ordering likely comes from Tile. Not read: the readers of half_s, front.py, order inside lib, and gpsimd restrictions. These stay open with small weight. Does the check agree that the kernel passes?

## Verdict

1. The change loads vectors as rows, brings switch_g_a through bank 1 into ga1f and the rows of six, eight and sloperow through bank 7 into colv, ba2 and bx2, reads the core number from index, and moves owner, flag and receiver work.
2. counti and row16: numbers writes them on vector; build rewrites and reads them on gpsimd. sections.py line 68 makes gpsimd wait for the vector count before build at line 70. Closed.
3. garow shares WU2+16384 with wext2. The gain copy on vector follows the PE turn, and line 68 covers it before prepare.zero; load_qkv waits for zeros. Closed.
4. six and eight end at N0+11520 at the latest, where wo1 starts, but inside wu2_5. This weighs most: sync now waits for the PE count holding the last matmul of columns before load_up (5, 6). Closed.
5. Bank 7 and colv: Act, vector and PE wait for columned before compaction (experts.py lines 4 to 18) reads colv and rewrites bank 7. Closed.
6. Tickets: stream.py lines 13 to 16 wait before a semaphore is reused. Closed.
7. gated and receiver: select's rstd wait follows first, a vector tick later than sel; nrow has a tick and receiver waits dve.n. Closed.
8. flag: overflow runs inside expert, read_flag follows expert, wu2_7 loads in bloom560/sections.py line 36. Cross-section order by Tile and gpsimd operation support were not read; open, likely harmless.

Forecast: passes.

## The check

~~~text
tile_stack_switch_bloom560_glmedge.py: 40 modules, 1773 lines
Relative error of output 0 in the simulator: 4.139e-03
Relative error of output 1 in the simulator: 6.875e-03
Relative error of output 2 in the simulator: 7.987e-03
1 passed
~~~

## What the pass rests on

The check answered that the kernel passes, with three relative errors below 1e-2. The wait of sync for the PE count ahead of load_up (5, 6) guards six and eight. Which other waits on the sync queue exist in src that could order the load of wu2_5 after the PE reads anyway?

~~~text
$ grep -rnE 'wait\((k\.)?(nc|n|self\.k\.nc|k\.nc)?\.?sync|stream\.queue|sync\.wait|nc\.sync' src
src/bloom560/sections.py:35:        k.dve.wait(k.nc.sync, biases)
src/bloom560/sections.py:54:        k.pe.wait(nc.sync, ticks[-1])
src/bloom560/sections.py:61:        k.pe.wait(nc.sync, k.pe.n)
src/bloom560/load.py:3:    k.pool.wait(k.nc.sync, zeros)
src/switch/fallback.py:19:        nc.sync.dma_start(out=a.fw[:, i, :, :], in_=ins[f"switch_w_{name}"][bass.ds(e, 1), :, columns].rearrange("e (p k) f -> p (e k) f", p=128))
src/switch/fallback.py:20:    nc.sync.dma_start(out=a.fd[:], in_=ins["switch_w_down"][bass.ds(e, 1), columns, :].rearrange("e p f -> p (e f)"))
src/switch/sections.py:28:        k.pid, k.pid_sp = k.find(nc.vector, got_i), k.find(nc.sync, got_i)
src/switch/sections.py:135:        k.pe.wait(nc.sync, k.pe.n)
src/common/stream.py:4:        self.queue = tc.nc.sync
src/common/stream.py:25:    k.act.wait(k.stream.queue, k.act.n)
src/common/stream.py:26:    k.dve.wait(k.stream.queue, k.dve.n)
src/common/exchange.py:43:        self.k.nc.sync.dma_start(out=self.rows[:, 0, :, :], in_=self.tile[:])
src/common/exchange.py:49:            self.k.nc.sync.dma_start(out=pieces(self.rows[b, 1:, :, :]), in_=pieces(self.every[1:, 32 * b : 32 * b + 32, :]))
src/common/exchange.py:61:            self.k.nc.sync.dma_start(out=self.out[16:, cols], in_=every[16:, :])
src/glmedge/sections.py:16:        k.pe.wait(k.nc.sync, k.pe.n)
~~~

Where do load_up, columned and the PE wait now stand in the changed src/switch/sections.py?

~~~text
$ grep -rnE 'load_up|columned|nc\.sync|k\.pe\.n|load_expert|dve\.n\)' src/switch/sections.py
28:        k.pid, k.pid_sp = k.find(nc.vector, got_i), k.find(nc.sync, got_i)
48:        load.load_expert(k, "gate")
50:        load.load_expert(k, "up")
69:        k.dve.wait(nc.gpsimd, k.dve.n)
74:        bloom_load.load_up(k, (0,))
103:        bloom_load.load_up(k, (1,))
127:        columned = columns.columns(k, a.bank(7))
130:            k.dve.wait(engine, columned)
132:        got_down = load.load_expert(k, "down")
134:        bloom_load.load_up(k, (3, 4))
135:        k.pe.wait(nc.sync, k.pe.n)
136:        bloom_load.load_up(k, (5, 6))
~~~

load_expert("down") stands ahead of load_up in expert and could carry a wait of its own. What do load_expert and the other loads in src/switch/load.py put on the queue, and does one of them wait for an engine?

~~~text
$ cat -n src/switch/load.py | sed -n '1,40p'
1	import concourse.bass as bass
2	from src.common.kernel import src
3	from src.switch.config import D
4	def load_bias(k):
5	    st, a, pb = k.stream, k.a, k.ins["switch_pos_bias"]
6	    return (
7	        st.load(a.bias_a, a.bias_a[:], src(pb, k.half_sp * (2 * 2047), (1, 128), (1, 1920))),
8	        st.load(a.bias_b, a.bias_b[:], src(pb, 2047 + 512 - k.half_sp * 512, (1, 128), (1, 1408))),
9	    )
10	def load_out_projection(k):
11	    w, wo1 = k.ins["switch_w_o"][:, :].rearrange("(g h p) c -> h p g c", h=3, p=64), k.a.wo1
12	    for h in range(2):
13	        for rows, head in ((slice(0, 64), 2 * h), (slice(64, 128), 1)):
14	            k.stream.load(wo1, wo1[rows, h::2, :], w[head, :, :, :])
15	def load_own_tokens(k):
16	    k.stream.load(k.a.xo, k.a.xo[:], src(k.ins["switch_x"], k.pid_sp * (32 * D), (256 * D, 4), (D, 32), (1, D)))
17	def load_expert(k, name):
18	    tile = getattr(k.a, f"w_e_{name}")
19	    w = k.ins[f"switch_w_{name}"][bass.ds(k.pid_sp, 1), :, :].rearrange("e (p k) f -> p (e k) f", p=128)
20	    n = tile.shape[1] // 3
21	    return [k.stream.load(tile, tile[:, n * i : n * i + n, :], w[:, n * i : n * i + n, :]) for i in range(3)]
~~~

The list showed no other PE wait on sync inside expert, and load_expert in src/switch/load.py carries no wait of its own. In src/switch/sections.py line 135 stands between the loads of wu2_4 and wu2_5. Does the check catch the load of wu2_5 over six and eight once line 135 is gone?

In expert, line 135 makes sync wait for the PE count that follows the last matmul of columns before load_up (5, 6) is issued. wu2_5 covers WU2+40960 to WU2+49152; six and eight lie between WU2+44288 and N0+11520, that is WU2+48896, within it. The ring in stream.py waits for earlier loads alone, and load_expert adds no engine wait. Without line 135 the DMA that writes wu2_5 has no order after the PE reads of six and eight, so the race detector should report a write against a read.

~~~diff
--- a/src/switch/sections.py
+++ b/src/switch/sections.py
@@ -132,7 +132,6 @@
         got_down = load.load_expert(k, "down")
         bloom_load.load_out_projection(k, (1,))
         bloom_load.load_up(k, (3, 4))
-        k.pe.wait(nc.sync, k.pe.n)
         bloom_load.load_up(k, (5, 6))
         ready = experts.compaction(k)
         aside = chain(prepare.alongside(k), route.overflow(k))
~~~

Likely a data race: the kernel should build, and the simulator should stop with RaceCondition between the sync DMA into wu2_5 and a PE matmul of columns that reads six or eight in the section switch_experts.

~~~text
tile_stack_switch_bloom560_glmedge.py: 40 modules, 1772 lines
E   concourse.bass_interp.WorkerRaceCondition: Worker process crashed during simulation: 1 (exit code 1), 2 (exit code 1), 3 (exit code 1), 4 (exit code 1), 5 (exit code 1), 6 (exit code 1), 7 (exit code 1), 8 (exit code 1)
E   Worker 1 raised bass_rust.RaceCondition: Single-core race (core 0)
E   WRITE(timed_kernel/wu2_5_192) without proper synchronization with prior op READ(timed_kernel/six_112) which is PE instruction #427, but this WRITE is only synchronized with PE instructions through #425. The current op is SDMA packets on HWDGE queue of SP (qSPDynamicHW) engines 0,1,2,3,4,5,6,7,8,9,10,11,12,13,14,15 (#52 on engine 0).
E   Prior Instruction I-1278 :  PE Matmult wait:S[load0]>=64 out=[dt.float32@ps_set+3584:[[4096, 128], [1, 3]]] in=[dt.bfloat16@timed_kernel/ident_100_set:[[128, 3], [1, 3]], dt.bfloat16@timed_kernel/six_112_set:[[1032, 3], [6, 128]]] start_tensor_calc=True stop_tensor_calc=True tile_size=(32, 128) tile_position=(0, 0)  layer=timed_kernel
E   Current Instruction I-1317 :  SP DMACopy wait:S[load4]>=96 out=[dt.bfloat16@timed_kernel/wu2_5_192_set:[[4096, 128], [1, 4096]]] in=[dt.bfloat16@bloom560_w_up_set+20480:[[32768, 128], [1, 4096]]] queue=qSPDynamicHW mode=Copy oob_is_err=True cce_op=AluOpType.bypass single_packet=False ant_dge_precooked=True  update:S[load4]+=16 layer=timed_kernel
E   Prior READ AP: PhysicalAccessPattern(ap=[[1032, 3], [6, 128]], offset=0, dtype=dt.bfloat16, dynamic_ap_info=None, memref='timed_kernel/six_112', memsetref='timed_kernel/six_112_set', shape_register=None, bass_ap=None)
E   Current WRITE AP: PhysicalAccessPattern(ap=[[4096, 128], [1, 4096]], offset=0, dtype=dt.bfloat16, dynamic_ap_info=None, memref='timed_kernel/wu2_5_192', memsetref='timed_kernel/wu2_5_192_set', shape_register=None, bass_ap=None)
E   Shadow view of prior READ:569
E   Shadow view of current WRITE:628
E   Prior Instruction Traceback:
E     File "test_sim_stack_switch_bloom560_glmedge.py", line 1161, in test_tile_stack_switch_bloom560_glmedge
E       _rtest()
E     File "test_sim_stack_switch_bloom560_glmedge.py", line 867, in test_tile_stack_switch_bloom560_glmedge
E       _ret = tile_stack_switch_bloom560_glmedge_kernel(tc, ins, outs)
E     File "src/main.py:29, in tile_stack_switch_bloom560_glmedge_kernel
E       schedule__run(k)
E     File "src/schedule.py:16, in schedule__run
E       switch_sections__expert(k)
E     File "src/switch/sections.py:127, in switch_sections__expert
E       columned = common_columns__columns(k, a.bank(7))
E     File "src/common/columns.py:30, in common_columns__columns
E       put(3 * i, 3, a.six[0:3, i:768:6])
E     File "src/common/columns.py:28, in <lambda>
E       put = lambda at, rows, x, m=128: nc.tensor.matmul(out[0:m, at : at + rows], x, ident[0:rows, 0:rows], start=True, stop=True)
E   Current Instruction Traceback:
E     File "test_sim_stack_switch_bloom560_glmedge.py", line 1161, in test_tile_stack_switch_bloom560_glmedge
E       _rtest()
E     File "test_sim_stack_switch_bloom560_glmedge.py", line 867, in test_tile_stack_switch_bloom560_glmedge
E       _ret = tile_stack_switch_bloom560_glmedge_kernel(tc, ins, outs)
E     File "src/main.py:29, in tile_stack_switch_bloom560_glmedge_kernel
E       schedule__run(k)
E     File "src/schedule.py:16, in schedule__run
E       switch_sections__expert(k)
E     File "src/switch/sections.py:135, in switch_sections__expert
E       bloom560_load__load_up(k, (5, 6))
E     File "src/bloom560/load.py:17, in bloom560_load__load_up
E       k.stream.load(tile, tile[:], w[:, c, :])
E     File "src/common/stream.py:15, in load
E       self.queue.dma_start(out=out, in_=in_).then_inc(sem, 16)
E   caused by RuntimeError: in instruction I-1317: OpDebugInfo(OpDebugInfoData { op_name: None, tensorizer_id: None, filename: Some("tile_stack_switch_bloom560_glmedge.py"), lineno: Some(92), bass_funcname: Some("common_stream__Stream.load"), kernel_name: Some("test_tile_stack_switch_bloom560_glmedge:timed_kernel"), 
E   (The other workers' errors are in this exception's `raised`, and on stderr.)
1 failed
~~~

## Why

In expert of src/switch/sections.py, PE matmuls issued by columns.columns (src/common/columns.py) read the tile six, and load_up (5, 6) then writes wu2_5, whose bytes include those of six. The sync queue issues that load behind k.pe.wait(nc.sync, k.pe.n), whose count includes the last matmul of columns. The changed kernel passed; with this line alone removed, worker 1 raised RaceCondition: the write of wu2_5 was synchronized with PE through instruction #425, while the read of six was #427. The runs do not isolate the other guards, such as the wait of gpsimd for the vector count before constants.build.

In these two runs, the load of wu2_5 over bytes of six, which PE reads earlier in the same section, failed without the sync queue's wait for PE and held with it.

Read before the verdict: src/switch/experts.py:1-70, src/common/constants.py:1-60, src/common/stream.py:1-70, src/common/order.py:1-80, src/switch/sections.py:44-123, src/switch/plan.py:1-60, src/switch/route.py:7-86, src/switch/outproj.py:1-75, src/switch/fallback.py:1-70.
